# Will this change to a Trainium2 kernel pass its check?

The kernel runs 3 model parts in a row (dinov, qwen, clip) on the 8 cores of one Trainium2 chip. It is written with Tile and Bass and kept as a source tree under src/, which a build step joins into one file. The check builds it, runs it in the instruction-level simulator with the race detector on, and compares the outputs with a reference. The source before the change passes.

## The change

~~~diff
--- a/src/main.py
+++ b/src/main.py
@@ -8,7 +8,8 @@
 from src.dinov.kernel import run as run_dinov
 from src.dinov.plan import plan as plan_dinov
 from src.dinov.common import input_shard_spec as spec_dinov
-from src.qwen.kernel import tile_qwen25_bias_two_layers_t640_kernel as run_qwen
+from src.qwen.kernel import run as run_qwen
+from src.qwen.plan import plan as plan_qwen
 from src.qwen.kernel import input_shard_spec as spec_qwen
 from src.clip.main import tile_clip_text_quick_two_layers_t640_kernel as run_clip
 from src.clip.main import input_shard_spec as spec_clip
@@ -40,13 +41,13 @@
     return x
 def tile_stack_dinov_qwen_clip_kernel(tc, ins, outs):
     exchange = Exchange(tc)
-    for i, (name, run, spec, shape) in enumerate(LAYERS):
-        mine = {k[len(name) + 1 :]: v for k, v in ins.items() if k.startswith(name + "_")}
-        if i:
-            mine["x"] = hand_on(tc, name, outs[i - 1], shape, spec().get("x"))
-            run(tc, mine, [outs[i]])
-        else:
-            with contextlib.ExitStack() as stack:
-                arena = Arena(tc, stack, [consts.plan(), plan_dinov()])
-                run(tc, arena.layers[name], exchange, consts.Consts(tc.nc, arena.layers["shared"]), mine, outs[i])
+    mine = {name: {k[len(name) + 1 :]: v for k, v in ins.items() if k.startswith(name + "_")} for name, *_ in LAYERS}
+    with contextlib.ExitStack() as stack:
+        arena = Arena(tc, stack, [consts.plan(), plan_dinov(), plan_qwen()])
+        shared = consts.Consts(tc.nc, arena.layers["shared"])
+        run_dinov(tc, arena.layers["dinov"], exchange, shared, mine["dinov"], outs[0])
+        mine["qwen"]["x"] = hand_on(tc, "qwen", outs[0], LAYERS[1][3], None)
+        run_qwen(tc, arena.layers["qwen"], exchange, shared, mine["qwen"], outs[1])
+    mine["clip"]["x"] = hand_on(tc, "clip", outs[1], LAYERS[2][3], None)
+    run_clip(tc, mine["clip"], [outs[2]])
 
--- a/src/qwen/attn.py
+++ b/src/qwen/attn.py
@@ -1,6 +1,7 @@
 from types import SimpleNamespace
+from src.common.consts import EPS
 from src.qwen.common import (
-    ACTF, ALU, BF16, CHUNKS, CT, D, E, EPS, F32, HQ, KT, NEG, N_CORES, OT, P, PT, ROWS, RP, RT, SCALE, T,
+    ACTF, ALU, BF16, CHUNKS, CT, D, E, F32, HQ, KT, NEG, N_CORES, OT, P, PT, ROWS, RP, RT, SCALE, T,
 )
 from src.qwen.sched import Need
 from src.qwen.comm import gather_h2, kv_exchange, kv_slots
@@ -12,16 +13,16 @@
 HEAT_TURN, HEAT_MIX = 3, 2
 def rstd_by_table(cx, name, total, n):
     nc = cx.nc
-    r = cx.work.tile([total.shape[0], n], F32, name=name, tag="rstd", bufs=2)
+    r = cx.tile("rstd", [total.shape[0], n], F32, name)
     nc.scalar.activation(out=r[:], in_=total, func=ACTF.Ln, scale=1.0 / D, bias=cx.eps[:total.shape[0], 0:1])
     nc.scalar.activation(out=r[:], in_=r[:], func=ACTF.Exp, scale=-0.5)
     return r[:]
 def rstd_by_pow(cx, name, total):
     nc = cx.nc
-    r = cx.work.tile([OT, 2], F32, name=name, tag="rcol", bufs=2)
+    r = cx.tile("rcol", [OT, 2], F32, name)
     nc.vector.tensor_scalar(out=r[:, 0:1], in0=total, scalar1=1.0 / D, scalar2=EPS, op0=ALU.mult, op1=ALU.add)
     nc.gpsimd.tensor_tensor(out=r[:, 1:2], in0=r[:, 0:1], in1=cx.mhalf[:], op=ALU.pow)
-    dg = cx.work.tile([OT, OT], F32, name=name + "_d", tag="rdiag", bufs=2)
+    dg = cx.tile("rdiag", [OT, OT], F32, name + "_d")
     nc.vector.tensor_scalar_mul(dg[:], cx.ident32[:OT, :OT], r[:, 1:2])
     yield 0, 1500
     ps = cx.bank(name + "_b", F32, 1, 0)
@@ -31,8 +32,8 @@
 def first_norm(cx, ch):
     nc = cx.nc
     xin = cx.xin[ch]
-    sq = cx.wts.tile([PT, D], BF16, name=f"sq{ch}", tag=f"wd{2 + ch}")
-    r = cx.work.tile([PT, 4], F32, name=f"r0_{ch}", tag="r0", bufs=2)
+    sq = cx.tile(f"sq{ch}", [PT, D], BF16)
+    r = cx.tile("r0", [PT, 4], F32, f"r0_{ch}")
     nc.scalar.activation(out=sq[:], in_=xin[:], func=ACTF.Square, accum_out=r[:, 0:1])
     nc.scalar.activation(out=r[:, 1:2], in_=r[:, 0:1], func=ACTF.Ln, scale=1.0 / D, bias=cx.eps[:PT])
     nc.scalar.activation(out=r[:, 2:3], in_=r[:, 1:2], func=ACTF.Exp, scale=-0.5)
@@ -42,12 +43,12 @@
         mm = nc.tensor.transpose(xps[:, k * PT:(k + 1) * PT], xin[:, k:D:KT], cx.ident[:PT, :PT])
     passed(cx, ("x", 0, ch, 0), mm)
     view = xps[:, :KT * PT].rearrange("p (k t) -> p k t", t=PT)
-    h1 = cx.work.tile([P, KT, PT], BF16, name=f"h1_0_{ch}", tag="h1", bufs=2)
+    h1 = cx.tile("h1", [P, KT, PT], BF16, f"h1_0_{ch}")
     for ks in (slice(0, 6), slice(6, 12)):
         nc.vector.tensor_tensor(out=h1[:, ks], in0=view[:, ks], in1=cx.gpk[:, ks].unsqueeze(2).to_broadcast([P, 6, PT]), op=ALU.mult)
     yield 1000, 300
-    tables = cx.work.tile([P, 3, PT], F32, name=f"tab{ch}", tag="tab", bufs=2)
-    inv = cx.work.tile([P, PT], BF16, name=f"inv{ch}", tag="inv", bufs=2)
+    tables = cx.tile("tab", [P, 3, PT], F32, f"tab{ch}")
+    inv = cx.tile("inv", [P, PT], BF16, f"inv{ch}")
     def finish():
         ps = cx.bank(f"ps_r{ch}", F32, 0, 0)
         for i in (1, 0):
@@ -67,7 +68,7 @@
     yield 400, 0
 def rstd_of(cx, x, name, by_table):
     nc = cx.nc
-    sq = cx.work.tile([P, KT, OT], BF16, name=name + "_sq", tag="osend", bufs=2)
+    sq = cx.tile("osend", [P, KT, OT], BF16, name + "_sq")
     nc.scalar.activation(out=sq[:], in_=x[:], func=ACTF.Square)
     yield 0, 800
     ps = cx.bank(name + "_ps", F32, 0 if by_table else 1, 0)
@@ -84,7 +85,7 @@
 def scaled(cx, out, x, r, gain, ks):
     nc = cx.nc
     n = ks.stop - ks.start
-    t = cx.work.tile([P, KT, OT], F32, name="nrm", tag="nrm", bufs=1)
+    t = cx.tile("nrm", [P, KT, OT], F32)
     nc.vector.tensor_tensor(out=t[:, ks], in0=x[:, ks], in1=r.unsqueeze(1).to_broadcast([P, n, OT]), op=ALU.mult)
     nc.vector.tensor_tensor(out=out, in0=t[:, ks], in1=gain[:, ks].unsqueeze(2).to_broadcast([P, n, OT]), op=ALU.mult)
 def later_norm(cx, l, ch):
@@ -101,7 +102,7 @@
     half = E // 2
     shape = [half, heads, PT]
     cos, sin = tables[:, 0].unsqueeze(1), tables[:, 1].unsqueeze(1)
-    a, b = (cx.work.tile([P, heads, PT], F32, name=n, tag=f"{n}{heads}", bufs=1) for n in ("ropea", "ropeb"))
+    a, b = (cx.tile(f"{n}{heads}", [P, heads, PT], F32, n) for n in ("ropea", "ropeb"))
     nc.vector.tensor_tensor(out=b[:half], in0=src[half:], in1=sin[half:].to_broadcast(shape), op=ALU.mult)
     nc.vector.tensor_tensor(out=b[half:], in0=src[:half], in1=sin[:half].to_broadcast(shape), op=ALU.mult)
     nc.vector.tensor_tensor(out=a[:], in0=src, in1=cos.to_broadcast([P, heads, PT]), op=ALU.mult)
@@ -131,7 +132,7 @@
     cx.drv.post("kv", l, ch, wait=WAIT_KV if l else 5000)
 def queries(cx, l, ch):
     nc, w, h1 = cx.nc, cx.w[l], cx.h1[ch]
-    qT = cx.work.tile([P, HQ, PT], BF16, name=f"qT{l}_{ch}", tag="qT", bufs=2)
+    qT = cx.tile("qT", [P, HQ, PT], BF16, f"qT{l}_{ch}")
     cx.qT[ch] = qT[:].rearrange("p h t -> p (h t)")
     for part in range(2):
         ps = cx.bank(f"ps_q{l}_{ch}_{part}", F32, l, ch)
@@ -156,24 +157,24 @@
         self.keys = self.n * CT
         self.blocks = [(at, min(P, self.keys - at)) for at in range(0, self.keys, P)]
         self.full = sum(size == P for at, size in self.blocks)
-        self.pT = cx.work.tile([P, T // P, ROWS], BF16, name=f"pT{l}_{ch}", tag="pT", bufs=1)
+        self.pT = cx.tile("pT", [P, T // P, ROWS], BF16, f"pT{l}_{ch}")
         self.p, self.top, self.max_of, self.s = {}, {}, {}, None
     def score(self, r):
         cx, nc, l, ch, n = self.cx, self.cx.nc, self.l, self.ch, self.n
         if n > 1 or r % 2 == 0:
-            self.s = cx.score.tile([P, CHUNKS, 512], F32, name=f"ps_s{l}_{ch}_{r}", tag="s")
+            self.s = cx.psum("s", [P, CHUNKS, 512], F32, f"ps_s{l}_{ch}_{r}")
         s = self.s if n > 1 else self.s[:, r % 2:r % 2 + 1]
         for c in range(n):
             mm = nc.tensor.matmul(s[:RP, c, :CT], cx.qT[ch][:, r * RP:(r + 1) * RP], cx.kT[:, c * CT:(c + 1) * CT], start=True, stop=True)
         passed(cx, ("s", l, ch, r), mm)
         mask = cx.mask[:, 0:r + 2:r + 1, :] if n > 1 else cx.mask[:, 1 + r:2 + r, :]
-        sm = cx.work.tile([RP, CHUNKS, CT], F32, name=f"sm{l}_{ch}_{r}", tag="sm", bufs=2)
-        self.top[r] = top = cx.work.tile([RP, 4], F32, name=f"top{l}_{ch}_{r}", tag="top", bufs=4)
+        sm = cx.tile("sm", [RP, CHUNKS, CT], F32, f"sm{l}_{ch}_{r}")
+        self.top[r] = top = cx.tile("top", [RP, 4], F32, f"top{l}_{ch}_{r}")
         if n == 1 and r % 2:
             cx.tc.declare_no_dep(mm.ins, self.max_of[r - 1].ins.name, reason="the two score tiles are on banks of their own")
         self.max_of[r] = nc.vector.tensor_tensor_reduce(out=sm[:, :n], in0=s[:RP, :n, :CT], in1=mask, scale=-SCALE, scalar=-2 * NEG,
                                        op0=ALU.add, op1=ALU.min, accum_out=top[:, 0:1])
-        self.p[r] = p = cx.work.tile([RP, T], BF16, name=f"p{l}_{ch}_{r}", tag="p", bufs=2)
+        self.p[r] = p = cx.tile("p", [RP, T], BF16, f"p{l}_{ch}_{r}")
         nc.scalar.activation(out=p[:, :self.keys], in_=sm[:, :n].rearrange("p c t -> p (c t)"), func=ACTF.Exp,
                              bias=top[:, 0:1], scale=-1.0, accum_out=top[:, 1:2])
     def normalize(self, r):
@@ -224,14 +225,14 @@
     ps = cx.bank(f"ps_mix{l}_{ch}", F32, l, ch)
     for b, (at, size) in enumerate(blocks):
         nc.tensor.matmul(ps[:, :ROWS], cx.v[:size, b, :], sx.pT[:size, b, :], start=b == 0, stop=b == len(blocks) - 1)
-    mix = cx.work.tile([P, HQ, PT], BF16, name=f"mix{l}_{ch}", tag="mix", bufs=2)
+    mix = cx.tile("mix", [P, HQ, PT], BF16, f"mix{l}_{ch}")
     nc.scalar.copy(mix[:].rearrange("p h t -> p (h t)"), ps[:, :ROWS])
     cx.mix[ch] = mix
     heat(cx, HEAT_MIX)
     yield 246 * len(blocks), 700
 def project(cx, l, ch):
     nc, w, mix = cx.nc, cx.w[l], cx.mix[ch]
-    send = cx.work.tile([P, KT, OT], BF16, name=f"osend{l}_{ch}", tag="osend", bufs=2)
+    send = cx.tile("osend", [P, KT, OT], BF16, f"osend{l}_{ch}")
     recv = cx.orecv[ch]
     x = cx.x[ch]
     for i in range(2):
@@ -251,7 +252,7 @@
 def ffn_input(cx, l, ch, by_table=False):
     r = yield from rstd_of(cx, cx.x[ch], f"n2_{l}_{ch}", by_table)
     n = cx.split[ch]
-    h2 = cx.work.tile([P, n, KT // n, OT], BF16, name=f"h2_{l}_{ch}", tag="h2", bufs=2)
+    h2 = cx.tile("h2", [P, n, KT // n, OT], BF16, f"h2_{l}_{ch}")
     every = cx.h2in[ch]
     for i in range(n):
         scaled(cx, h2[:, i], cx.x[ch], r, g_m(cx, l), slice(i * KT // n, (i + 1) * KT // n))
@@ -259,11 +260,11 @@
     cx.h2[ch] = lambda k: every[:, k * n // KT, :, k % (KT // n), :]
 def landing(cx, l, ch, pair):
     n = cx.split[ch] = 3 if l == ch == 0 else 1
-    cx.orecv[ch] = cx.work.tile([P, KT, OT], BF16, name=f"orecv{l}_{ch}", tag="orecv", bufs=2)
-    cx.h2in[ch] = cx.big.tile([P, n, N_CORES, KT // n, OT], BF16, name=f"h2all{l}_{ch}", tag="h2all", bufs=2)
+    cx.orecv[ch] = cx.tile("orecv", [P, KT, OT], BF16, f"orecv{l}_{ch}")
+    cx.h2in[ch] = cx.tile("h2all", [P, n, N_CORES, KT // n, OT], BF16, f"h2all{l}_{ch}")
     outs = [*kv_slots(cx, ch), cx.orecv[ch][:], *(cx.h2in[ch][:, i] for i in range(n))]
     if pair:
-        cx.h1in[ch] = cx.work.tile([P, 2, KT, OT], BF16, name=f"h1_{l}_{ch}", tag="h1", bufs=2)
+        cx.h1in[ch] = cx.tile("h1", [P, 2, KT, OT], BF16, f"h1_{l}_{ch}")
         outs.append(cx.h1in[ch][:, 1])
     return outs, 2 + n + pair
 def chain(cx, l, ch):
--- a/src/qwen/common.py
+++ b/src/qwen/common.py
@@ -17,7 +17,6 @@
 F = 8960 // N_CORES
 FT = 9
 SCALE = 0.088388348
-EPS = 1e-6
 NEG = -1.0e37
 def fw(m):
     return min(P, F - m * P)
--- a/src/qwen/ffn.py
+++ b/src/qwen/ffn.py
@@ -12,7 +12,7 @@
     return lambda k: t[:, k, at:at + fw(m)]
 def gate_up(cx, l, ch):
     nc, w, h2 = cx.nc, cx.w[l], cx.h2[ch]
-    hid = cx.big.tile([P, FT, CT], BF16, name=f"hid{l}_{ch}", tag="hid", bufs=1)
+    hid = cx.tile("hid", [P, FT, CT], BF16, f"hid{l}_{ch}")
     parts = range(KT // QUANTUM)
     both = ("gate", "up")
     order = [(m, which, part) for m in range(FT) for which in both for part in parts]
@@ -22,14 +22,14 @@
     for m, which, part in order:
         n, cols = fw(m), tile_cols(w, which, m)
         if part == 0:
-            banks[m, which] = cx.ffn.tile([P, 512], F32, name=f"ps_{which}{l}_{ch}_{m}", tag="f")
+            banks[m, which] = cx.psum("f", [P, 512], F32, f"ps_{which}{l}_{ch}_{m}")
         ps = banks[m, which][:n, :CT]
         for k in range(part * QUANTUM, (part + 1) * QUANTUM):
             mm = nc.tensor.matmul(ps, cols(k), h2(k), start=k == 0, stop=k == KT - 1)
             if k == 0 and which == "gate":
                 passed(cx, ("g", l, ch, m), mm)
         if part == parts[-1] and which == "gate":
-            th = ths[m] = cx.work.tile([P, CT], F32, name="th", tag="th", bufs=2)
+            th = ths[m] = cx.tile("th", [P, CT], F32)
             nc.scalar.activation(out=th[:n], in_=ps, func=ACTF.Tanh, scale=0.5)
             nc.vector.tensor_scalar(out=th[:n], in0=th[:n], scalar1=0.5, scalar2=0.5, op0=ALU.mult, op1=ALU.add)
             nc.vector.tensor_tensor(out=th[:n], in0=th[:n], in1=ps, op=ALU.mult)
@@ -43,13 +43,13 @@
     yin = cx.yin[ch]
     take = add_piece if l + 1 < LAYERS else finish_piece
     for i, (lo, hi) in enumerate(PIECES):
-        send = cx.big.tile([P, N_CORES, hi - lo, OT], BF16, name=f"ysend{l}_{ch}_{lo}", tag="ysend", bufs=2)
+        send = cx.tile("ysend", [P, N_CORES, hi - lo, OT], BF16, f"ysend{l}_{ch}_{lo}")
         for m in range(lo, hi):
             if solo:
                 solo_down_tile(cx, l, ch, m, send, m - lo)
                 yield FT * 164, 0
                 continue
-            ps = cx.ffn.tile([P, 512], F32, name=f"ps_y{l}_{ch}_{m}", tag="f")
+            ps = cx.psum("f", [P, 512], F32, f"ps_y{l}_{ch}_{m}")
             for k in range(FT):
                 n = last if k == FT - 1 else P
                 mm = nc.tensor.matmul(ps[:, :CT], w.down[m // 3][:n, k, (m % 3) * P:(m % 3 + 1) * P], hid[:n, k, :],
@@ -63,7 +63,7 @@
         scatter_y(cx, yin[i], send[:])
         cx.drv.spawn(take(cx, l, ch, i, yin[i]), rank=0, wait=FIRST_WAIT if l == ch == 0 and hi == KT else 5200)
 def y_landing(cx, l, ch):
-    whole = cx.big.tile([P, N_CORES * KT * OT], BF16, name=f"yrecv{l}_{ch}", tag="yrecv", bufs=1)
+    whole = cx.tile("yrecv", [P, N_CORES * KT * OT], BF16, f"yrecv{l}_{ch}")
     cx.yin[ch] = []
     for lo, hi in PIECES:
         part = whole[:, N_CORES * lo * OT:N_CORES * hi * OT]
@@ -74,7 +74,7 @@
     lo, hi = PIECES[i]
     n = (hi - lo) * OT
     flat = recv.rearrange("p r m t -> p r (m t)")
-    s = cx.work.tile([P, 4, n], F32, name="ysum", tag="ysum", bufs=1)
+    s = cx.tile("ysum", [P, 4, n], F32)
     nc.vector.tensor_tensor(out=s[:], in0=flat[:, 0:4], in1=flat[:, 4:8], op=ALU.add)
     nc.vector.tensor_tensor(out=s[:, 0:2], in0=s[:, 0:2], in1=s[:, 2:4], op=ALU.add)
     nc.vector.tensor_tensor(out=s[:, 0], in0=s[:, 0], in1=s[:, 1], op=ALU.add)
@@ -85,17 +85,16 @@
     if PIECES[i][1] == KT:
         cx.drv.post("y", l, ch, wait=3200)
     yield 0, 0
-OUT_PARTS = ("wo0", "wo1", "wq00", "wq01")
 OUT_GROUPS = (((0, 1, 2, 3),), ((0,), (1,), (2, 3)))
 def out_landing(cx):
-    tiles = [cx.wts.tile([P, N_CORES, (hi - lo) * P], BF16, name=f"every{lo}", tag=tag) for tag, (lo, hi) in zip(OUT_PARTS, PIECES)]
+    tiles = [cx.tile(f"every{lo}", [P, N_CORES, (hi - lo) * P], BF16) for lo, hi in PIECES]
     cx.every = [[t[at:at + OT] for t in tiles] for at in (0, 64)]
     return [t[:, 1:] for half in cx.every for t in half], sum(len(g) for g in OUT_GROUPS)
 def finish_piece(cx, l, ch, i, recv):
     nc = cx.nc
     lo, hi = PIECES[i]
     group = next(g for g in OUT_GROUPS[ch] if i in g)
-    xb = cx.work.tile([P, hi - lo, OT], BF16, name=f"xb{ch}_{i}", tag="xb", bufs=4)
+    xb = cx.tile("xb", [P, hi - lo, OT], BF16, f"xb{ch}_{i}")
     sum_piece(cx, ch, i, recv, out=xb[:].rearrange("p m t -> p (m t)"))
     yield 0, 0 if ch and hi == KT else 2000
     yield Need("out link")
@@ -115,7 +114,7 @@
             if core.rank == 0:
                 for j in group:
                     cols = slice(PIECES[j][0] * P, PIECES[j][1] * P)
-                    out = cx.outs[0][ch * CT:(ch + 1) * CT, cols].rearrange("(r t) d -> t r d", t=OT)
+                    out = cx.out[ch * CT:(ch + 1) * CT, cols].rearrange("(r t) d -> t r d", t=OT)
                     nc.sync.dma_start(out=out, in_=cx.every[ch][j])
     if hi == KT:
         cx.drv.post("out", ch, wait=4000)
--- a/src/qwen/kernel.py
+++ b/src/qwen/kernel.py
@@ -1,10 +1,8 @@
 from types import SimpleNamespace
-import concourse.bass as bass
 from concourse import mybir
-from src.qwen.common import CHUNKS, ENG, F32, LAYERS, P
+from src.qwen.common import CHUNKS, ENG, F32, LAYERS, OT, P, PT
 from src.qwen.sched import Driver, Need
-from src.common.exchange import Exchange
-from src.qwen.setup import alloc, consts, identity, load_params, load_positions, load_rope, load_x, params, rope_tables
+from src.qwen.setup import alloc, zero_fills, load_params, load_positions, load_rope, load_x, params, rope_tables
 from src.qwen.prefetch import load_kv, plan
 from src.qwen.attn import chain, landing
 from src.qwen.ffn import down, gate_up, out_landing, y_landing
@@ -53,12 +51,12 @@
 def heat(cx, n, cols=512):
     if not cx.early or not n:
         return
-    junk = cx.ffn.tile([P, 512], F32, name=f"junk{cx.nc.next_id()}", tag="f")
+    junk = cx.psum("f", [P, 512], F32, f"junk{cx.nc.next_id()}")
     for _ in range(n):
         cx.nc.tensor.matmul(junk[:, :cols], cx.ones[:], cx.ones[:, 0:1].to_broadcast([P, cols]), start=True, stop=True)
 def bank(cx, name, dt, l, ch):
-    pool, tag = (cx.ffn, "f") if cx.early and l == ch == 0 else (cx.att, "m")
-    return pool.tile([P, 2048 // mybir.dt.size(dt)], dt, name=name, tag=tag)
+    slot = "f" if cx.early and l == ch == 0 else "m"
+    return cx.psum(slot, [P, 2048 // mybir.dt.size(dt)], dt, name)
 def after_setup(cx):
     rope_tables(cx)
     yield 200, 0
@@ -70,11 +68,13 @@
     yield Need(*event)
     yield from gen
 ARRIVALS = {("wkv", 0): 6000, ("wkv", 1): 12300, ("wq", 0): 11300, ("wq", 1): 13800, ("wq", 2): 16000, ("wq", 3): 18500}
-def context(tc, ins, outs):
-    cx = SimpleNamespace(tc=tc, nc=tc.nc, ins=ins, outs=outs)
+def context(tc, tiles, exchange, consts, ins, out):
+    cx = SimpleNamespace(tc=tc, nc=tc.nc, ins=ins, out=out, tile=tiles.tile, psum=tiles.bank)
+    cx.ident, cx.ones, cx.ones32, cx.eps = consts.ident, consts.ones, consts.ones_f, consts.eps
+    cx.ident32, cx.mhalf = consts.ident_f[0:PT, 0:PT], consts.minus_half[0:OT]
     cx.early = True
     cx.drv = Driver(idle=lambda now, until: warm(cx, now, until))
-    cx.exchange = Exchange(tc)
+    cx.exchange = exchange
     cx.plan, cx.loads, cx.lanes = plan(), [], []
     cx.sets = []
     cx.w = [SimpleNamespace(q={}, gate=[], up=[], down=[]) for _ in range(LAYERS)]
@@ -82,28 +82,18 @@
         setattr(cx, name, {})
     cx.bank = lambda *args: bank(cx, *args)
     return cx
-def tile_qwen25_bias_two_layers_t640_kernel(tc, ins, outs):
+def run(tc, tiles, exchange, consts, ins, out):
     nc = tc.nc
-    cx = context(tc, ins, outs)
-    with (
-        tc.tile_pool(name="keep", bufs=1) as cx.keep,
-        tc.tile_pool(name="wts", bufs=1) as cx.wts,
-        tc.tile_pool(name="work", bufs=1) as cx.work,
-        tc.tile_pool(name="big", bufs=1) as cx.big,
-        tc.tile_pool(name="ffn", bufs=4, space=bass.MemoryType.PSUM) as cx.ffn,
-        tc.psum_pool(name="score", bufs=1) as cx.score,
-        tc.psum_pool(name="att", bufs=2) as cx.att,
-        tc.manual_schedule(engines={ENG.PE, ENG.Activation, ENG.DVE, ENG.Pool}),
-    ):
+    cx = context(tc, tiles, exchange, consts, ins, out)
+    with tc.manual_schedule(engines={ENG.PE, ENG.Activation, ENG.DVE, ENG.Pool}):
         alloc(cx)
         load_x(cx, 0)
         load_kv(cx, 0)
         load_rope(cx)
         nc.scalar.preload_act_table_set("natural_log_exp_and_others")
-        identity(cx)
+        zero_fills(cx)
         load_params(cx)
         load_positions(cx)
-        consts(cx)
         relink(cx, *(landing(cx, 0, ch, pair=False) for ch in range(CHUNKS)))
         cx.drv.expect(ARRIVALS)
         cx.drv.spawn(after_setup(cx), rank=0, wait=6400)
--- /dev/null
+++ b/src/qwen/plan.py
@@ -0,0 +1,33 @@
+from src.common.arena import Plan
+def plan():
+    p = Plan("qwen")
+    at = p.row(
+        "kept", "down:passes", mask=3200, kT=1280, vT=1280, v=1280, prm=192, gpk=32, rope=640, pos=64, prows=256
+    )
+    at = p.row(at, "down:last", x0=1920, x1=1920)
+    p.row(
+        at, "chains:passes", rstd=(160, 2), r0=(32, 2), inv=(160, 2), top=(32, 4), rcol=(32, 2), rdiag=(160, 2),
+        ropea1=320, ropeb1=320,
+    )
+    at = p.row("early", "chains:last", xb=(320, 4))
+    p.row(at, "chains:passes", sm=(2560, 2), pT=4800, ropea3=960)
+    at = p.row("queue", "down:passes", wk=3072, wv=3072, wq10=4608, wq11=4608)
+    p.row(at, "last:start", every8=4096)
+    p.row(at + 4608, "last:start", every10=4096)
+    at = p.row(at, "down:passes", wq00=4608, wq01=4608)
+    p.row(at, "down:last", wgate0=6144, wup0=6144)
+    at = p.row("late", "chains:last", hid=5760, h2all=(7680, 2), yrecv=7680, ysend=(2560, 2), ysum=2560)
+    p.row(at, "chains:passes", h2=(960, 2))
+    at = p.row("wide", "chains:passes", h1=(1920, 2), tab=(960, 2), qT=(960, 2), nrm=1920)
+    p.row(at, "last:start", every0=8192)
+    p.row(at + 9216, "last:start", every4=8192)
+    at = p.row(at, "down:passes", wo0=9216, wo1=9216)
+    for i, slots in enumerate((dict(xin0=3072), dict(xin1=3072), dict(sq0=3072, cs=1024), dict(sq1=3072, brow=2048))):
+        p.row(at + 6912 * i, "down:chains", **slots)
+    at = p.row(at, "passes:last", wd0=6912, wd1=6912, wd2=6912, wd3=6912)
+    p.row(at, "chains:last", wgate1=6144, wup1=6144, wgate4=2304, wup4=2304)
+    at = p.row("right", "chains:last", wgate2=6144, wup2=6144, wgate3=6144, wup3=6144, th=(1280, 2))
+    p.row(at, "chains:passes", orecv=(960, 2), ropeb3=960, p=(1280, 2), mix=(960, 2), osend=(960, 2))
+    p.banks(0, "chains:last", f=(1, 4), s=2, m=(1, 2))
+    return p
+
--- a/src/qwen/prefetch.py
+++ b/src/qwen/prefetch.py
@@ -23,14 +23,14 @@
     cx.loads.append(section)
 def load_kv(cx, l, anchor=None):
     w = cx.w[l]
-    w.kv = [cx.wts.tile([P, KT, E], BF16, name=f"w{i}{l}", tag=f"w{i}") for i in "kv"]
+    w.kv = [cx.tile(f"w{i}", [P, KT, E], BF16, f"w{i}{l}") for i in "kv"]
     for i, t in zip("kv", w.kv):
         load(cx, t, [(t[:], by_row(cx, f"w_{i}", l))], anchor, window=4 if l else None)
 def load_q(cx, l, parts, anchor=None):
     w = cx.w[l]
     for part in parts:
         for half in range(2):
-            t = cx.wts.tile([P, KT // 2, 3 * E], BF16, name=f"wq{l}_{part}{half}", tag=f"wq{part}{half}")
+            t = cx.tile(f"wq{part}{half}", [P, KT // 2, 3 * E], BF16, f"wq{l}_{part}{half}")
             src = by_row(cx, "w_q", l)[:, half * 6:half * 6 + 6, part * 3 * E:(part + 1) * 3 * E]
             load(cx, t, [(t[:, k:k + 3], src[:, k:k + 3]) for k in (0, 3)], anchor, window=4 if l else None)
             w.q[part, half] = t
@@ -38,7 +38,7 @@
     w = cx.w[l]
     w.o = []
     for i in range(2):
-        t = cx.wts.tile([P, HQ, D // 2], BF16, name=f"wo{l}_{i}", tag=f"wo{i}")
+        t = cx.tile(f"wo{i}", [P, HQ, D // 2], BF16, f"wo{l}_{i}")
         src = by_row(cx, "w_o", l)[:, :, i * D // 2:(i + 1) * D // 2]
         load(cx, t, [(t[:, h:h + 2], src[:, h:h + 2]) for h in range(0, HQ, 2)], anchor, window=4 if l else None)
         w.o.append(t)
@@ -46,7 +46,7 @@
     w = cx.w[l]
     cols = slice(2 * i * P, min(F, (2 * i + 2) * P))
     for name in ("gate", "up"):
-        t = cx.wts.tile([P, KT, cols.stop - cols.start], BF16, name=f"w{name}{l}_{i}", tag=f"w{name}{i}")
+        t = cx.tile(f"w{name}{i}", [P, KT, cols.stop - cols.start], BF16, f"w{name}{l}_{i}")
         src = by_row(cx, f"w_{name}", l)[:, :, cols]
         load(cx, t, [(t[:, k:k + 6], src[:, k:k + 6]) for k in (0, 6)], anchor, window=None if l == i == 0 else 4)
         getattr(w, name).append(t)
@@ -54,7 +54,7 @@
     w, src = cx.w[l], cx.ins["w_down"][l]
     full = (FT - 1) * P
     cols = slice(i * 3 * P, (i + 1) * 3 * P)
-    t = cx.wts.tile([P, FT, 3 * P], BF16, name=f"wd{l}_{i}", tag=f"wd{i}")
+    t = cx.tile(f"wd{i}", [P, FT, 3 * P], BF16, f"wd{l}_{i}")
     rows = src[:full, cols].rearrange("(k p) n -> p k n", p=P)
     load(cx, t, [(t[:, k:k + 4, :], rows[:, k:k + 4]) for k in (0, 4)] + [(t[:F - full, FT - 1, :], src[full:, cols])], anchor)
     w.down.append(t)
--- a/src/qwen/setup.py
+++ b/src/qwen/setup.py
@@ -1,8 +1,7 @@
 import numpy as np
-from concourse.masks import make_identity
 from src.common.topology import arms
 from src.qwen.common import (
-    ALU, BF16, CHUNKS, CT, D, E, ENG, EPS, F32, HQ, KT, LAYERS, NEG, N_CORES, OT, P, PT, RP, RT, SYNC, T,
+    ALU, BF16, CHUNKS, CT, D, E, ENG, F32, HQ, KT, LAYERS, NEG, N_CORES, OT, P, PT, RP, RT, SYNC, T,
 )
 def position_table():
     table = np.zeros((N_CORES, RP, RT + N_CORES), np.float32)
@@ -15,29 +14,22 @@
             table[c, :, RT + b] = OT * (c ^ b)
     return table
 def alloc(cx):
-    pool = cx.keep
-    cx.ident = pool.tile([P, P], BF16, name="ident")
-    cx.ones = pool.tile([P, P], BF16, name="ones")
-    cx.ident32 = pool.tile([PT, PT], F32, name="ident32")
-    cx.ones32 = pool.tile([PT, P], F32, name="ones32")
-    cx.mhalf = pool.tile([OT, 1], F32, name="mhalf")
-    cx.eps = pool.tile([P, 1], F32, name="eps")
-    cx.prm = pool.tile([P, 2 * LAYERS * KT], F32, name="prm")
-    cx.gpk = pool.tile([P, KT], BF16, name="gpk")
-    cx.brow = cx.big.tile([P, (HQ + 2) * E], BF16, name="brow", tag="hid", bufs=1)
-    cx.rope = pool.tile([P, CHUNKS, 2, PT], BF16, name="rope")
-    cx.mask = pool.tile([RP, 1 + RT, CT], BF16, name="mask")
-    cx.kT = pool.tile([P, T], BF16, name="kT")
-    cx.vT = pool.tile([P, T], BF16, name="vT")
-    cx.v = pool.tile([P, T // P, E], BF16, name="v")
-    cx.cs = pool.tile([PT, CHUNKS, 4, E // 2], BF16, name="cs")
-    cx.pos = pool.tile([RP, RT + N_CORES], F32, name="pos")
-    cx.rows = pool.tile([P, P], BF16, name="prows")
-    cx.x = [pool.tile([P, KT, OT], F32, name=f"x{ch}") for ch in range(CHUNKS)]
+    cx.prm = cx.tile("prm", [P, 2 * LAYERS * KT], F32)
+    cx.gpk = cx.tile("gpk", [P, KT], BF16)
+    cx.brow = cx.tile("brow", [P, (HQ + 2) * E], BF16)
+    cx.rope = cx.tile("rope", [P, CHUNKS, 2, PT], BF16)
+    cx.mask = cx.tile("mask", [RP, 1 + RT, CT], BF16)
+    cx.kT = cx.tile("kT", [P, T], BF16)
+    cx.vT = cx.tile("vT", [P, T], BF16)
+    cx.v = cx.tile("v", [P, T // P, E], BF16)
+    cx.cs = cx.tile("cs", [PT, CHUNKS, 4, E // 2], BF16)
+    cx.pos = cx.tile("pos", [RP, RT + N_CORES], F32)
+    cx.rows = cx.tile("prows", [P, P], BF16)
+    cx.x = [cx.tile(f"x{ch}", [P, KT, OT], F32) for ch in range(CHUNKS)]
 def load_x(cx, ch, anchor=None):
     nc, tc = cx.nc, cx.tc
     rows = cx.ins["x"].rearrange("(h t) d -> t h d", h=CHUNKS)
-    cx.xin[ch] = cx.wts.tile([PT, D], BF16, name=f"xin{ch}", tag=f"wd{ch}")
+    cx.xin[ch] = cx.tile(f"xin{ch}", [PT, D], BF16)
     for core in arms(tc, ENG.SP):
         for here, there in sides(core):
             inst = nc.sync.dma_start(out=cx.xin[ch][here, :], in_=rows[there, ch, :])
@@ -76,20 +68,12 @@
     return cx.prm[:, l * KT:(l + 1) * KT]
 def g_m(cx, l):
     return cx.prm[:, (LAYERS + l) * KT:(LAYERS + l + 1) * KT]
-def identity(cx):
+def zero_fills(cx):
     nc = cx.nc
-    make_identity(nc, cx.ident[:])
     nc.vector.memset(cx.brow[:], 0.0)
-    nc.vector.memset(cx.ones[:], 1.0)
     nc.vector.memset(cx.rows[64:, :], 0.0)
-def consts(cx):
-    nc = cx.nc
-    nc.vector.memset(cx.eps[:], EPS)
-    nc.vector.memset(cx.ones32[:], 1.0)
-    nc.vector.memset(cx.mhalf[:], -0.5)
     nc.vector.memset(cx.mask[:, 0, :], 0.0)
     nc.vector.memset(cx.v[:], 0.0)
-    nc.vector.tensor_copy(cx.ident32[:], cx.ident[:PT, :PT])
 def params(cx):
     nc = cx.nc
     ps = cx.bank("ps_prm", BF16, 0, 1)
@@ -110,7 +94,7 @@
     nc.vector.tensor_scalar_mul(cx.rope[half:, :, 1], view[half:, :, 1], -1.0)
 def masks(cx):
     nc = cx.nc
-    both = cx.work.tile([RP, 2, N_CORES, OT], F32, name="steps", tag="sm", bufs=2)
+    both = cx.tile("sm", [RP, 2, N_CORES, OT], F32, "steps")
     step, keys = both[:, 0], both[:, 1]
     nc.gpsimd.iota(step, pattern=[[0, N_CORES], [1, OT]], base=0, channel_multiplier=0, allow_small_or_imprecise_dtypes=True)
     nc.vector.tensor_tensor(out=keys, in0=step, in1=cx.pos[:, RT:].unsqueeze(2).to_broadcast([RP, N_CORES, OT]), op=ALU.add)
--- a/src/qwen/solo.py
+++ b/src/qwen/solo.py
@@ -9,11 +9,11 @@
 def solo_gate_up(cx, l, ch):
     nc, w = cx.nc, cx.w[l]
     h2, gathered = cx.h2[ch], cx.h2in[ch]
-    hid = cx.hid[ch] = cx.big.tile([P, FT, CT], BF16, name=f"hid{l}_{ch}", tag="hid", bufs=1)
+    hid = cx.hid[ch] = cx.tile("hid", [P, FT, CT], BF16, f"hid{l}_{ch}")
     for m in range(FT):
         n = fw(m)
-        th = cx.work.tile([P, CT], F32, name="th", tag="th", bufs=2)
-        banks = [cx.ffn.tile([P, 512], F32, name=f"ps_{which}{l}_{ch}_{m}", tag="f") for which in ("gate", "up")]
+        th = cx.tile("th", [P, CT], F32)
+        banks = [cx.psum("f", [P, 512], F32, f"ps_{which}{l}_{ch}_{m}") for which in ("gate", "up")]
         gate, up = (bank[:n, :CT] for bank in banks)
         summed, bent, out = semaphores(cx)
         reads = [w.gate[m // 2], w.up[m // 2], gathered]
@@ -38,7 +38,7 @@
     last = F - (FT - 1) * P
     cols = slice(m % 3 * P, (m % 3 + 1) * P)
     summed, _, out = semaphores(cx)
-    ps = cx.ffn.tile([P, 512], F32, name=f"ps_y{l}_{ch}_{m}", tag="f")
+    ps = cx.psum("f", [P, 512], F32, f"ps_y{l}_{ch}_{m}")
     with cx.tc.tile_critical(name=f"down{l}_{ch}_{m}", done={(summed, 1): [hid, w], (out, 1): [ps, send]}):
         for k in range(FT):
             n = last if k == FT - 1 else P
~~~

## Review

The diff moves every qwen tile from Tile pools into slots of src.common.arena's Plan and hands in the shared constants. This look asks where the Arena, Plan, row and banks definitions stand, and who uses them.

~~~text
$ grep -rnE 'class Arena|class Plan|def (row|banks|tile|bank|plan|hand_on)\b|Consts|minus_half|ident_f|ones_f|EPS|\.eps\b' src
src/qwen/common.py:20:EPS = 1e-6
src/qwen/setup.py:5:    ALU, BF16, CHUNKS, CT, D, E, ENG, EPS, F32, HQ, KT, LAYERS, NEG, N_CORES, OT, P, PT, RP, RT, SYNC, T,
src/qwen/setup.py:24:    cx.eps = pool.tile([P, 1], F32, name="eps")
src/qwen/setup.py:87:    nc.vector.memset(cx.eps[:], EPS)
src/qwen/attn.py:3:    ACTF, ALU, BF16, CHUNKS, CT, D, E, EPS, F32, HQ, KT, NEG, N_CORES, OT, P, PT, ROWS, RP, RT, SCALE, T,
src/qwen/attn.py:16:    nc.scalar.activation(out=r[:], in_=total, func=ACTF.Ln, scale=1.0 / D, bias=cx.eps[:total.shape[0], 0:1])
src/qwen/attn.py:22:    nc.vector.tensor_scalar(out=r[:, 0:1], in0=total, scalar1=1.0 / D, scalar2=EPS, op0=ALU.mult, op1=ALU.add)
src/qwen/attn.py:37:    nc.scalar.activation(out=r[:, 1:2], in_=r[:, 0:1], func=ACTF.Ln, scale=1.0 / D, bias=cx.eps[:PT])
src/qwen/prefetch.py:61:def plan():
src/qwen/kernel.py:59:def bank(cx, name, dt, l, ch):
src/main.py:23:def hand_on(tc, name, y, shape, spec):
src/main.py:51:                run(tc, arena.layers[name], exchange, consts.Consts(tc.nc, arena.layers["shared"]), mine, outs[i])
src/common/arena.py:32:class Plan:
src/common/arena.py:35:    def row(self, at, life, **slots):
src/common/arena.py:37:    def banks(self, at, life, **slots):
src/common/arena.py:61:    def tile(self, slot, shape, dtype, name=None):
src/common/arena.py:63:    def bank(self, slot, shape, dtype, name=None):
src/common/arena.py:65:class Arena:
src/common/consts.py:3:EPS = 1e-6
src/common/consts.py:4:def plan():
src/common/consts.py:6:    p.row("shared", "ln1:rest", ident=256, ident_f=512, ones=256, ones_f=512, eps=32, minus_half=32)
src/common/consts.py:8:class Consts:
src/common/consts.py:12:        self.ident_f, self.ones_f = (tiles.tile(n, [P, P], F32) for n in ("ident_f", "ones_f"))
src/common/consts.py:13:        self.eps, self.minus_half = (tiles.tile(n, [P, 1], F32) for n in ("eps", "minus_half"))
src/common/consts.py:16:        nc.gpsimd.memset(self.ident_f[:], 0.0)
src/common/consts.py:18:            out=self.ident_f[:],
src/common/consts.py:19:            in_=self.ident_f[:],
src/common/consts.py:26:        nc.gpsimd.tensor_copy(self.ident[:], self.ident_f[:])
src/common/consts.py:27:        nc.vector.memset(self.eps[:], EPS)
src/common/consts.py:29:        nc.vector.memset(self.ones_f[:], 1.0)
src/common/consts.py:30:        nc.vector.memset(self.minus_half[:], -0.5)
src/clip/common.py:28:EPS = 1e-05
src/clip/common.py:76:    def tile(self, name, shape, dtype):
src/clip/common.py:87:    def bank(self, tag, shape, dtype=F32):
src/clip/norm.py:4:from src.clip.common import ACTF, ALU, BF16, DIM, EPS, F32, GROUP, MT, P, bcast
src/clip/norm.py:51:    nc.vector.tensor_scalar(var[:], ps[:], 1.0 / DIM, EPS, op0=ALU.mult, op1=ALU.add)
src/clip/setup.py:3:from src.clip.common import ACTF, ALU, BF16, BLK, CHUNKS, DIES, DIM, EPS, F32, FT, GROUP, HD, LAYERS, MASKED, MT, P
src/clip/setup.py:118:    nc.vector.tensor_scalar(var[0:n, :], mv[0:n, 1:2], EPS, None, op0=ALU.add)
src/dinov/common.py:43:        self.ident, self.ident_f, self.ones, self.ones_f, self.eps = c.ident, c.ident_f, c.ones, c.ones_f, c.eps
src/dinov/guard.py:37:        self.k.nc.tensor.transpose(self.bank[0:6, 0:P], self.k.top[:], self.k.ident_f[:])
(47 lines in all)
~~~

The definitions stand in src/common/arena.py (Plan line 32, Arena line 65) and src/common/consts.py, whose shared row has life ln1:rest. This look, taken from that grep, asks how a row is placed, what a life means, and which STAGES order "last:start" or "down:chains" names.

~~~text
$ cat -n src/common/arena.py | sed -n '1,80p'
1	import math
2	from concourse import mybir
3	from src.common.names import P
4	STAGES = (
5	    "ln1", "attend", "oproj", "gates", "down",
6	    "chains", "passes", "last",
7	    "start", "rest",
8	)
9	BANK_BYTES = 2048
10	SIZES = {
11	    "shared": 1600,
12	    "kept": 12544,
13	    "small": 1376,
14	    "early": 12288,
15	    "queue": 36864,
16	    "late": 38656,
17	    "wide": 72640,
18	    "right": 36864,
19	}
20	AREAS, END = {}, 0
21	for _name, _size in SIZES.items():
22	    AREAS[_name] = END
23	    END += _size
24	class Slot:
25	    def __init__(self, start, size, bufs, life):
26	        first, _, last = life.partition(":")
27	        self.start, self.size, self.bufs, self.end = start, size, bufs, start + size * bufs
28	        self.first, self.last = STAGES.index(first), STAGES.index(last or first)
29	    def meets(self, other):
30	        bytes_meet = self.start < other.end and other.start < self.end
31	        return bytes_meet and self.first <= other.last and other.first <= self.last
32	class Plan:
33	    def __init__(self, layer):
34	        self.layer, self.sbuf, self.psum = layer, {}, {}
35	    def row(self, at, life, **slots):
36	        return self._row(self.sbuf, AREAS.get(at, at), life, slots)
37	    def banks(self, at, life, **slots):
38	        return self._row(self.psum, at, life, slots)
39	    def _row(self, space, at, life, slots):
40	        for name, size in slots.items():
41	            assert name not in space, f"{self.layer}: slot {name} is planned twice"
42	            size, bufs = size if isinstance(size, tuple) else (size, 1)
43	            space[name] = Slot(at, size, bufs, life)
44	            at = space[name].end
45	        return at
46	def check(plans, space, end):
47	    slots = [(f"{p.layer}.{name}", s) for p in plans for name, s in getattr(p, space).items()]
48	    for i, (name, s) in enumerate(slots):
49	        assert s.end <= end, f"{space}: {name} ends at {s.end}, behind {end}"
50	        for other, o in slots[:i]:
51	            assert not s.meets(o), f"{space}: {name} ({s.start}-{s.end}) and {other} ({o.start}-{o.end}) meet"
52	class Tiles:
53	    def __init__(self, arena, plan):
54	        self.arena, self.plan = arena, plan
55	    def _tile(self, pool, space, unit, slot, shape, dtype, name):
56	        s = space[slot]
57	        size = math.prod(shape[1:]) * mybir.dt.size(dtype)
58	        assert shape[0] <= P and size <= s.size * unit, f"{self.plan.layer}.{slot}: {shape} needs {size} bytes"
59	        tag = f"{self.plan.layer}_{slot}"
60	        return pool.tile(shape, dtype, name=name or tag, tag=tag, bufs=s.bufs, offset=s.start * unit)
61	    def tile(self, slot, shape, dtype, name=None):
62	        return self._tile(self.arena.sbuf, self.plan.sbuf, 1, slot, shape, dtype, name)
63	    def bank(self, slot, shape, dtype, name=None):
64	        return self._tile(self.arena.psum, self.plan.psum, BANK_BYTES, slot, shape, dtype, name)
65	class Arena:
66	    def __init__(self, tc, stack, plans):
67	        check(plans, "sbuf", END)
68	        check(plans, "psum", 8)
69	        self.sbuf = stack.enter_context(tc.sbuf_pool(name="sbuf", bufs=1, reuse_waits="tile"))
70	        self.psum = stack.enter_context(tc.psum_pool(name="psum", bufs=1, reuse_waits="tile"))
71	        self.layers = {p.layer: Tiles(self, p) for p in plans}
~~~

Lines 24-51 and 60 show that a stage only enters the overlap assertion, while byte placement comes from offset=s.start * unit; lines 69-70 open the pools with reuse_waits="tile". From the diff's alloc, zero_fills and rope hunks, this look asks who writes and reads brow, cs, prows, pos, v and mask in setup.py.

~~~text
$ cat -n src/qwen/setup.py | sed -n '36,115p'
36	    cx.x = [pool.tile([P, KT, OT], F32, name=f"x{ch}") for ch in range(CHUNKS)]
37	def load_x(cx, ch, anchor=None):
38	    nc, tc = cx.nc, cx.tc
39	    rows = cx.ins["x"].rearrange("(h t) d -> t h d", h=CHUNKS)
40	    cx.xin[ch] = cx.wts.tile([PT, D], BF16, name=f"xin{ch}", tag=f"wd{ch}")
41	    for core in arms(tc, ENG.SP):
42	        for here, there in sides(core):
43	            inst = nc.sync.dma_start(out=cx.xin[ch][here, :], in_=rows[there, ch, :])
44	            if anchor is not None:
45	                tc.add_manual_dep(inst.ins, anchor.ins.name, SYNC, reason="behind the first chunk's loads")
46	def sides(core):
47	    c = core.rank
48	    return [(slice(i * OT, (i + 1) * OT), slice(who * OT, (who + 1) * OT)) for i, who in enumerate((c, c ^ 1))]
49	def load_rope(cx):
50	    nc, tc = cx.nc, cx.tc
51	    nc.scalar.dma_start(out=cx.gpk[:], in_=cx.ins["g_a"][0].rearrange("(p k) -> p k", k=KT))
52	    cos, sin = (cx.ins[name].rearrange("(h t) d -> t h d", h=CHUNKS) for name in ("cos", "sin"))
53	    for core in arms(tc, ENG.Activation):
54	        for here, there in sides(core):
55	            nc.scalar.dma_start(out=cx.cs[here, :, 0, :], in_=cos[there, :, :])
56	            nc.scalar.dma_start(out=cx.cs[here, :, 2, :], in_=sin[there, :, :])
57	def load_positions(cx):
58	    nc, tc = cx.nc, cx.tc
59	    pos = nc.inline_tensor(position_table(), name="positions")
60	    for core in arms(tc, ENG.Pool):
61	        nc.gpsimd.dma_start(out=cx.pos[:], in_=pos[core.rank])
62	B_Q = 2 * LAYERS * KT
63	B_K = B_Q + LAYERS * HQ
64	B_V = B_K + LAYERS
65	def load_params(cx):
66	    nc = cx.nc
67	    at = 0
68	    for name in ("b_k", "b_v", "b_q"):
69	        row = cx.ins[name][0:1, :]
70	        nc.gpsimd.dma_start(out=cx.brow[0:1, at:at + row.shape[1]], in_=row)
71	        at += row.shape[1]
72	    for name, at in (("b_k", B_K), ("b_v", B_V), ("b_q", B_Q), ("g_m", LAYERS * KT), ("g_a", 0)):
73	        src = cx.ins[name].rearrange("l (k p) -> (l k) p", p=P)
74	        nc.gpsimd.dma_start(out=cx.rows[at:at + src.shape[0], :], in_=src)
75	def g_a(cx, l):
76	    return cx.prm[:, l * KT:(l + 1) * KT]
77	def g_m(cx, l):
78	    return cx.prm[:, (LAYERS + l) * KT:(LAYERS + l + 1) * KT]
79	def identity(cx):
80	    nc = cx.nc
81	    make_identity(nc, cx.ident[:])
82	    nc.vector.memset(cx.brow[:], 0.0)
83	    nc.vector.memset(cx.ones[:], 1.0)
84	    nc.vector.memset(cx.rows[64:, :], 0.0)
85	def consts(cx):
86	    nc = cx.nc
87	    nc.vector.memset(cx.eps[:], EPS)
88	    nc.vector.memset(cx.ones32[:], 1.0)
89	    nc.vector.memset(cx.mhalf[:], -0.5)
90	    nc.vector.memset(cx.mask[:, 0, :], 0.0)
91	    nc.vector.memset(cx.v[:], 0.0)
92	    nc.vector.tensor_copy(cx.ident32[:], cx.ident[:PT, :PT])
93	def params(cx):
94	    nc = cx.nc
95	    ps = cx.bank("ps_prm", BF16, 0, 1)
96	    nc.tensor.transpose(ps[:, :B_Q], cx.rows[:B_Q, :], cx.ident[:B_Q, :B_Q])
97	    nc.vector.tensor_copy(cx.prm[:], ps[:, :B_Q])
98	def rope_tables(cx):
99	    nc = cx.nc
100	    half = E // 2
101	    both = cx.cs[:].rearrange("p c (i j) e -> p c i j e", i=2)
102	    nc.vector.tensor_copy(both[:, :, :, 1], both[:, :, :, 0])
103	    ps = cx.bank("ps_rope", BF16, 0, 1)
104	    view = ps[:, :2 * CHUNKS * PT].rearrange("p (c i t) -> p c i t", c=CHUNKS, i=2)
105	    for ch in range(CHUNKS):
106	        for i in range(2):
107	            nc.tensor.transpose(view[:, ch, i], cx.cs[:, ch, 2 * i:2 * i + 2, :].rearrange("p a e -> p (a e)"), cx.ident[:PT, :PT])
108	    nc.vector.tensor_copy(cx.rope[:, :, 0], view[:, :, 0])
109	    nc.vector.tensor_copy(cx.rope[:half, :, 1], view[:half, :, 1])
110	    nc.vector.tensor_scalar_mul(cx.rope[half:, :, 1], view[half:, :, 1], -1.0)
111	def masks(cx):
112	    nc = cx.nc
113	    both = cx.work.tile([RP, 2, N_CORES, OT], F32, name="steps", tag="sm", bufs=2)
114	    step, keys = both[:, 0], both[:, 1]
115	    nc.gpsimd.iota(step, pattern=[[0, N_CORES], [1, OT]], base=0, channel_multiplier=0, allow_small_or_imprecise_dtypes=True)
~~~

Arena lines 69-70 open its pools with reuse_waits="tile" and line 60 gives pool.tile an offset. This look, from those lines, asks where lib/concourse defines reuse_waits and how a tile at a given offset waits for earlier overlapping tiles.

~~~text
$ grep -rnE reuse_waits lib/concourse
(library or docs, not printed)
~~~

The setup lines show DMAs filling brow and prows on gpsimd, and rope_tables and params reading cs and prows. The reuse_waits search pointed to tile_rust.pyi lines 787-815, tile_pool_deps_rust.pyi line 20 and mybir.pyi line 1304. From the diff's changed slots, this look asks who reads brow, rows, mhalf, ones32, xin and cs anywhere in src/qwen.

~~~text
$ grep -rnE 'brow\b|cx\.rows|mhalf|ones32|ident32|cx\.xin|cx\.cs\b|biases|cx\.keep|cx\.work|cx\.big\b|cx\.wts|outs\b|OUT_PARTS' src/qwen
src/qwen/setup.py:18:    pool = cx.keep
src/qwen/setup.py:21:    cx.ident32 = pool.tile([PT, PT], F32, name="ident32")
src/qwen/setup.py:22:    cx.ones32 = pool.tile([PT, P], F32, name="ones32")
src/qwen/setup.py:23:    cx.mhalf = pool.tile([OT, 1], F32, name="mhalf")
src/qwen/setup.py:27:    cx.brow = cx.big.tile([P, (HQ + 2) * E], BF16, name="brow", tag="hid", bufs=1)
src/qwen/setup.py:33:    cx.cs = pool.tile([PT, CHUNKS, 4, E // 2], BF16, name="cs")
src/qwen/setup.py:35:    cx.rows = pool.tile([P, P], BF16, name="prows")
src/qwen/setup.py:40:    cx.xin[ch] = cx.wts.tile([PT, D], BF16, name=f"xin{ch}", tag=f"wd{ch}")
src/qwen/setup.py:43:            inst = nc.sync.dma_start(out=cx.xin[ch][here, :], in_=rows[there, ch, :])
src/qwen/setup.py:55:            nc.scalar.dma_start(out=cx.cs[here, :, 0, :], in_=cos[there, :, :])
src/qwen/setup.py:56:            nc.scalar.dma_start(out=cx.cs[here, :, 2, :], in_=sin[there, :, :])
src/qwen/setup.py:70:        nc.gpsimd.dma_start(out=cx.brow[0:1, at:at + row.shape[1]], in_=row)
src/qwen/setup.py:74:        nc.gpsimd.dma_start(out=cx.rows[at:at + src.shape[0], :], in_=src)
src/qwen/setup.py:82:    nc.vector.memset(cx.brow[:], 0.0)
src/qwen/setup.py:84:    nc.vector.memset(cx.rows[64:, :], 0.0)
src/qwen/setup.py:88:    nc.vector.memset(cx.ones32[:], 1.0)
src/qwen/setup.py:89:    nc.vector.memset(cx.mhalf[:], -0.5)
src/qwen/setup.py:92:    nc.vector.tensor_copy(cx.ident32[:], cx.ident[:PT, :PT])
src/qwen/setup.py:96:    nc.tensor.transpose(ps[:, :B_Q], cx.rows[:B_Q, :], cx.ident[:B_Q, :B_Q])
src/qwen/setup.py:101:    both = cx.cs[:].rearrange("p c (i j) e -> p c i j e", i=2)
src/qwen/setup.py:107:            nc.tensor.transpose(view[:, ch, i], cx.cs[:, ch, 2 * i:2 * i + 2, :].rearrange("p a e -> p (a e)"), cx.ident[:PT, :PT])
src/qwen/setup.py:113:    both = cx.work.tile([RP, 2, N_CORES, OT], F32, name="steps", tag="sm", bufs=2)
src/qwen/attn.py:15:    r = cx.work.tile([total.shape[0], n], F32, name=name, tag="rstd", bufs=2)
src/qwen/attn.py:21:    r = cx.work.tile([OT, 2], F32, name=name, tag="rcol", bufs=2)
src/qwen/attn.py:23:    nc.gpsimd.tensor_tensor(out=r[:, 1:2], in0=r[:, 0:1], in1=cx.mhalf[:], op=ALU.pow)
src/qwen/attn.py:24:    dg = cx.work.tile([OT, OT], F32, name=name + "_d", tag="rdiag", bufs=2)
src/qwen/attn.py:25:    nc.vector.tensor_scalar_mul(dg[:], cx.ident32[:OT, :OT], r[:, 1:2])
src/qwen/attn.py:28:    nc.tensor.matmul(ps[:, :OT], cx.ones32[:OT], dg[:], start=True, stop=True)
src/qwen/attn.py:33:    xin = cx.xin[ch]
src/qwen/attn.py:34:    sq = cx.wts.tile([PT, D], BF16, name=f"sq{ch}", tag=f"wd{2 + ch}")
src/qwen/attn.py:35:    r = cx.work.tile([PT, 4], F32, name=f"r0_{ch}", tag="r0", bufs=2)
src/qwen/attn.py:45:    h1 = cx.work.tile([P, KT, PT], BF16, name=f"h1_0_{ch}", tag="h1", bufs=2)
src/qwen/attn.py:49:    tables = cx.work.tile([P, 3, PT], F32, name=f"tab{ch}", tag="tab", bufs=2)
src/qwen/attn.py:50:    inv = cx.work.tile([P, PT], BF16, name=f"inv{ch}", tag="inv", bufs=2)
src/qwen/attn.py:54:            nc.tensor.matmul(ps[:, i * PT:(i + 1) * PT], r[:, 2 + i:3 + i].to_broadcast([PT, P]), cx.ident32[:], start=True, stop=True)
src/qwen/attn.py:59:    bias = {name: (cx.brow[:, i * E:(i + 1) * E], inv[:]) for i, name in enumerate(order)}
src/qwen/attn.py:65:        nc.tensor.transpose(ps[:, k * OT:(k + 1) * OT], cx.xin[ch][:OT, k * P:(k + 1) * P], cx.ident[:OT, :OT])
src/qwen/attn.py:70:    sq = cx.work.tile([P, KT, OT], BF16, name=name + "_sq", tag="osend", bufs=2)
src/qwen/attn.py:87:    t = cx.work.tile([P, KT, OT], F32, name="nrm", tag="nrm", bufs=1)
src/qwen/attn.py:96:    whole = lambda i: (cx.rows[:], cx.ident[:, i:i + 1].to_broadcast([P, PT]))
(80 lines in all)
~~~

The reuse_waits search pointed to lib/concourse/tile_rust.pyi lines 787-815, whose text is still unread. This look, following from arena.py lines 69-70, asks how a pool with reuse_waits="tile" orders a new tile after older tiles on the same bytes.

~~~text
$ cat -n lib/concourse/tile_rust.pyi | sed -n '775,854p'
(library or docs, not printed)
~~~

Lines 59 and 96 of attn.py build the brow and whole-row bias operands; the stub lists reuse_waits without its rule. Hazards: brow and cs now lie under wd3 and wd2 instead of hid and keep; landings may overlay dinov bytes; one Exchange object is shared; hand_on lost its spec. From the diff's prefetch hunks, this look asks when wd3 and wd2 loads are traced.

~~~text
$ cat -n src/qwen/prefetch.py | sed -n '1,80p'
1	import concourse.tile as tile
2	from src.qwen.common import BF16, D, E, F, FT, HQ, KT, P, SYNC
3	from src.qwen.setup import load_x
4	def by_row(cx, name, l):
5	    if l == 0 and name in ("w_q", "w_k", "w_v"):
6	        return cx.ins[name][l].rearrange("(p k) n -> p k n", k=KT)
7	    return cx.ins[name][l].rearrange("(k p) n -> p k n", p=P)
8	LANES = 12
9	def load(cx, tile, parts, anchor=None, window=4):
10	    nc, tc = cx.nc, cx.tc
11	    lane = len(cx.loads) % LANES
12	    if lane == len(cx.lanes):
13	        cx.lanes.append(tc.alloc_semaphore(f"weights{lane}"))
14	    sem = cx.lanes[lane]
15	    with tc.tile_critical(name=f"load{len(cx.loads)}", done={(sem, 16 * len(parts)): [tile]}) as section:
16	        for out, in_ in parts:
17	            nc.sync.dma_start(out=out, in_=in_).then_inc(sem, 16)
18	    behind = [anchor.ins.name] if anchor is not None else []
19	    if window and len(cx.loads) >= window:
20	        behind.append(cx.loads[-window].name)
21	    for name in behind:
22	        tc.add_manual_dep(section, name, SYNC, reason="weight load pacing")
23	    cx.loads.append(section)
24	def load_kv(cx, l, anchor=None):
25	    w = cx.w[l]
26	    w.kv = [cx.wts.tile([P, KT, E], BF16, name=f"w{i}{l}", tag=f"w{i}") for i in "kv"]
27	    for i, t in zip("kv", w.kv):
28	        load(cx, t, [(t[:], by_row(cx, f"w_{i}", l))], anchor, window=4 if l else None)
29	def load_q(cx, l, parts, anchor=None):
30	    w = cx.w[l]
31	    for part in parts:
32	        for half in range(2):
33	            t = cx.wts.tile([P, KT // 2, 3 * E], BF16, name=f"wq{l}_{part}{half}", tag=f"wq{part}{half}")
34	            src = by_row(cx, "w_q", l)[:, half * 6:half * 6 + 6, part * 3 * E:(part + 1) * 3 * E]
35	            load(cx, t, [(t[:, k:k + 3], src[:, k:k + 3]) for k in (0, 3)], anchor, window=4 if l else None)
36	            w.q[part, half] = t
37	def load_o(cx, l, anchor=None):
38	    w = cx.w[l]
39	    w.o = []
40	    for i in range(2):
41	        t = cx.wts.tile([P, HQ, D // 2], BF16, name=f"wo{l}_{i}", tag=f"wo{i}")
42	        src = by_row(cx, "w_o", l)[:, :, i * D // 2:(i + 1) * D // 2]
43	        load(cx, t, [(t[:, h:h + 2], src[:, h:h + 2]) for h in range(0, HQ, 2)], anchor, window=4 if l else None)
44	        w.o.append(t)
45	def load_gate_up(cx, l, i, anchor=None):
46	    w = cx.w[l]
47	    cols = slice(2 * i * P, min(F, (2 * i + 2) * P))
48	    for name in ("gate", "up"):
49	        t = cx.wts.tile([P, KT, cols.stop - cols.start], BF16, name=f"w{name}{l}_{i}", tag=f"w{name}{i}")
50	        src = by_row(cx, f"w_{name}", l)[:, :, cols]
51	        load(cx, t, [(t[:, k:k + 6], src[:, k:k + 6]) for k in (0, 6)], anchor, window=None if l == i == 0 else 4)
52	        getattr(w, name).append(t)
53	def load_down(cx, l, i, anchor=None):
54	    w, src = cx.w[l], cx.ins["w_down"][l]
55	    full = (FT - 1) * P
56	    cols = slice(i * 3 * P, (i + 1) * 3 * P)
57	    t = cx.wts.tile([P, FT, 3 * P], BF16, name=f"wd{l}_{i}", tag=f"wd{i}")
58	    rows = src[:full, cols].rearrange("(k p) n -> p k n", p=P)
59	    load(cx, t, [(t[:, k:k + 4, :], rows[:, k:k + 4]) for k in (0, 4)] + [(t[:F - full, FT - 1, :], src[full:, cols])], anchor)
60	    w.down.append(t)
61	def plan():
62	    p = {}
63	    def at(anchor, *loads):
64	        p.setdefault(anchor, []).extend(loads)
65	    at(("x", 0, 0, 0), (load_x, 1), (load_q, 0, (0, 1)))
66	    at(("q", 0, 0, 1), (load_o, 0), (load_gate_up, 0, 0))
67	    at(("g", 0, 0, 0), *((load_gate_up, 0, i) for i in range(1, 5)))
68	    at(("g", 0, 0, 3), *((load_down, 0, i) for i in range(4)))
69	    at(("g", 0, 0, 6), (load_kv, 1), (load_q, 1, (0, 1)))
70	    at(("g", 0, 1, 1), (load_o, 1))
71	    at(("s", 1, 0, 0), *((load_gate_up, 1, i) for i in range(3)))
72	    at(("g", 1, 0, 1), (load_gate_up, 1, 3), (load_gate_up, 1, 4))
73	    at(("s", 1, 1, 0), *((load_down, 1, i) for i in range(4)))
74	    return p
75	def passed(cx, anchor, inst):
76	    cx.drv.log.append((cx.drv.now, anchor, inst.ins.name))
77	    for job, *args in cx.plan.pop(anchor, ()):
78	        job(cx, *args, anchor=inst)
~~~

Line 68 traces the wd loads at ("g",0,0,3), inside gate_up, after the hid tile that formerly displaced brow, so wd3 displaces it later. From the diff's Arena list, which adds plan_qwen beside plan_dinov, this look asks whether a dinov slot living through down shares bytes or banks with qwen's down slots, which arena.py line 51 would refuse.

~~~text
$ cat -n src/dinov/plan.py | sed -n '1,60p'
1	from src.common.arena import Plan
2	def plan():
3	    p = Plan("dinov")
4	    at = p.row("kept", "ln1:gates", x2=6912, gotA=2304, gotB=2304)
5	    p.row(at, "ln1:attend", zeros=1024)
6	    p.row(
7	        "small", "ln1:down", bias_qkv=32, ga=64, ba=32, head_rows=32, safe=32, scale=32, top=32, judge_tmp=128,
8	        any_unsafe=32, vec_rows=256, ffn_rows=256, vec=384, bo_ls=64,
9	    )
10	    p.row("early", "ln1:down", w0=12288)
11	    p.row("queue", "ln1:gates", w1=12288, w2=12288, w3=12288)
12	    p.row("right", "ln1:oproj", woA=24576, woB=12288)
13	    p.row("right", "gates:down", w8=12288, w9=12288, w10=12288)
14	    at = p.row(
15	        "late", "ln1:attend", h=27648, w_qkv=13824, q01=2304, k01=2304, qk2=2304, kq2=2304, v=3584, mix=3456,
16	        mixA=2304, mixB=2304, inv=96, own_x=6144, ls_row=3072, mix_exact=3456,
17	    )
18	    p.row(
19	        at, "ln1", xt0=3072, xt1=3072, xt2=3072, xt3=3072, xt4=3072, ln1_row=6144, bias_row=1152,
20	        sq_q01=2304, sq_k01=2304, sq_qk2=2304, stats=(96, 2), mv=(32, 2), rstd=(32, 2), xn=(3072, 2),
21	    )
22	    at = p.row(at, "attend", exp0=2048, exp1=2048, exp2=2048, exp3=2048, exp4=2048, exp5=2048)
23	    p.row(
24	        at, "attend", x_q=6912, x_k=6912, x_joined=3072, x_top=32, x_shift=32, x_prob=2304, x_total=32,
25	        x_probT=2304, x_inv=32, x_unsafe=32,
26	    )
27	    p.row(
28	        "late", "oproj:down", hid=9216, hid_got=9216, x2h=6912, rows0=1024, rows1=1024, rows2=1024, rows3=1024,
29	        rows4=512, rows5=512, every0=4096, every1=2048, every2=2048,
30	    )
31	    p.row(
32	        "wide", "oproj:gates", h2all=6912, w4=12288, w5=12288, w6=12288, w7=12288, xb=1728, c=3456,
33	        rstd2=288, act=(1152, 3),
34	    )
35	    p.row("wide", "down", y=(288, 3))
36	    p.banks(0, "ln1", turned0=1, turned1=1, pq01=(1, 2), pk01=(1, 2), pqk2=(1, 2))
37	    p.banks(0, "attend", score0=2, score1=2, acc=3, side=1)
38	    p.banks(0, "oproj:gates", b0=1, b1=1, b2=1, b3=1, b4=1, b5=1, b6=1, b7=1)
39	    p.banks(0, "down", down=(1, 5), turned=(1, 2))
40	    return p
~~~

No plan overlap results: dinov's down slots (small, early, right, late, the first 864 bytes of wide) meet no qwen down slot, since qwen's slots there begin at chains or behind wide 9600. From the diff's kernel.py hunks, this look asks how relink and run announce landings and what exchange calls the shared Exchange then receives.

~~~text
$ cat -n src/qwen/kernel.py | sed -n '10,72p'
10	from src.qwen.ffn import down, gate_up, out_landing, y_landing
11	from src.qwen.solo import solo_gate_up
12	def input_shard_spec():
13	    every = ("core_a", "core_b", "hbm")
14	    return {
15	        "w_q": (None, None, "hbm"),
16	        "w_k": (None, None, "hbm"),
17	        "w_v": (None, None, "hbm"),
18	        "b_q": (None, "hbm"),
19	        "b_k": (None, "hbm"),
20	        "b_v": (None, "hbm"),
21	        "w_o": (None, "hbm", None),
22	        "w_gate": (None, None, every),
23	        "w_up": (None, None, every),
24	        "w_down": (None, every, None),
25	    }
26	def relink(cx, *landings):
27	    cx.exchange.open([ap for outs, n in landings for ap in outs], sum(n for outs, n in landings))
28	def main(cx):
29	    drv = cx.drv
30	    steps = [(l, ch) for l in range(LAYERS) for ch in range(CHUNKS)]
31	    for i, (l, ch) in enumerate(steps):
32	        yield Need("h2", l, ch)
33	        if i == 0:
34	            cx.early = False
35	            cx.nc.scalar.preload_act_table_set("exp_and_others")
36	        cx.exchange.settle()
37	        solo = i + 1 == len(steps)
38	        yield from (solo_gate_up if solo else gate_up)(cx, l, ch)
39	        if i == 0:
40	            yield Need("sent", 0, 1)
41	            relink(cx, y_landing(cx, l, ch))
42	        yield from down(cx, l, ch, solo)
43	        if l + 1 < LAYERS:
44	            yield Need("h2", *steps[i + 1])
45	            relink(cx, landing(cx, l + 1, ch, pair=True), y_landing(cx, *steps[i + 1]))
46	            drv.spawn(after(("y", l, ch), chain(cx, l + 1, ch)), rank=1)
47	        elif ch == 0:
48	            yield Need("h2", *steps[i + 1])
49	            relink(cx, y_landing(cx, *steps[i + 1]), out_landing(cx))
50	            drv.post("out link")
51	def warm(cx, now, until):
52	    heat(cx, int((until - now) * 0.85 / 213), 256)
53	def heat(cx, n, cols=512):
54	    if not cx.early or not n:
55	        return
56	    junk = cx.ffn.tile([P, 512], F32, name=f"junk{cx.nc.next_id()}", tag="f")
57	    for _ in range(n):
58	        cx.nc.tensor.matmul(junk[:, :cols], cx.ones[:], cx.ones[:, 0:1].to_broadcast([P, cols]), start=True, stop=True)
59	def bank(cx, name, dt, l, ch):
60	    pool, tag = (cx.ffn, "f") if cx.early and l == ch == 0 else (cx.att, "m")
61	    return pool.tile([P, 2048 // mybir.dt.size(dt)], dt, name=name, tag=tag)
62	def after_setup(cx):
63	    rope_tables(cx)
64	    yield 200, 0
65	    cx.drv.post("rope")
66	    yield 0, 4000
67	    params(cx)
68	    yield 100, 0
69	def after(event, gen):
70	    yield Need(*event)
71	    yield from gen
72	ARRIVALS = {("wkv", 0): 6000, ("wkv", 1): 12300, ("wq", 0): 11300, ("wq", 1): 13800, ("wq", 2): 16000, ("wq", 3): 18500}
~~~

Lines 26-27 pass every landing AP and a count to exchange.open; line 36 settles before each gate_up, and the spec at lines 14-25 has no x, so None equals the old lookup for qwen. From relink and the now shared Exchange, this look asks how open orders landings after dinov's tiles and whether its counts carry over from dinov.

~~~text
$ cat -n src/common/exchange.py | sed -n '1,75p'
1	import concourse.bass as bass
2	from src.common.names import CORES, ENG
3	from src.common.topology import arms, arrivals, by_die, count
4	GROUPS = [list(range(CORES))]
5	class Exchange:
6	    def __init__(self, tc):
7	        self.tc, self.block, self.cc = tc, None, None
8	        self.unsettled = []
9	        self.owed = {}
10	        self.reading = []
11	    def open(self, landing, sems=0, kinds=(), reads=0):
12	        self.close()
13	        landing = [t if isinstance(t, bass.AP) else t[:] for t in landing]
14	        self.block = self.tc.collective(
15	            replica_groups=GROUPS, shared_outs=landing, sems=sems + len(kinds) + reads, alternate_barrier_sems=True
16	        )
17	        self.cc = self.block.__enter__()
18	        slots = list(self.cc.sems)
19	        self.free, self.kinds = slots[:sems], dict(zip(kinds, slots[sems:]))
20	        self.read_sems = slots[sems + len(kinds) :]
21	    def close(self):
22	        self.settle()
23	        self.settle_reads(0)
24	        if self.block:
25	            self.block.__exit__(None, None, None)
26	            self.block = None
27	    def _arrival(self, kind):
28	        return self.kinds[kind] if kind in self.kinds else self.take()
29	    def take(self):
30	        return self.free.pop(0)
31	    def broadcast(self, dst, src, later=False, **pattern):
32	        sem = self._arrival(None)
33	        gain = self.cc.remote_dma_broadcast_einops(dst, src, remote_sem=sem, **pattern)
34	        self.unsettled.append((self.cc, sem, gain, dst))
35	        if not later:
36	            self.settle()
37	    def settle(self):
38	        for cc, sem, gain, dst in self.unsettled:
39	            cc.wait_inc(sem, gain, acquire=[dst])
40	        self.unsettled.clear()
41	    def post(self, moves, landing, kind=None, sem=None, wait=True, then=None, sources=(), narrow=False):
42	        plan = [by_die(rank, moves(rank), narrow) for rank in range(CORES)]
43	        gains, sem, read = arrivals(plan), sem or self._arrival(kind), self._read_slot()
44	        alike = len(set(gains)) == 1 and not then
45	        for core in arms(self.tc, ENG.Pool, *([ENG.SP] if then else [])):
46	            if plan[core.rank]:
47	                self.cc.remote_dma_fused(self._transfers(core, plan[core.rank], sem), local_sem=read)
48	            else:
49	                self.cc.wait_entry_barrier(synchronizes=[])
50	            if wait and not alike:
51	                self._wait_here(core, sem, gains, landing, then)
52	        if read:
53	            (gain,) = {sum(count(engines) for engines, _ in sets) for sets in plan}
54	            self.reading.append((kind, read, gain, list(sources)))
55	        if wait and alike:
56	            self.cc.wait_inc(sem, gains[0], acquire=landing)
57	        if not wait:
58	            owed, there = self.owed.setdefault(sem, ([0] * CORES, []))
59	            owed[:] = [a + b for a, b in zip(owed, gains)]
60	            there += landing
61	    def arrive(self, sem):
62	        gains, landing = self.owed.pop(sem)
63	        for core in arms(self.tc, ENG.Pool):
64	            self._wait_here(core, sem, gains, landing, None)
65	    def _wait_here(self, core, sem, gains, landing, then):
66	        if gains[core.rank]:
67	            self.cc.wait_inc(sem, gains[core.rank], acquire=landing)
68	            if then:
69	                then()
70	    def _transfers(self, core, sets, sem):
71	        return [
72	            bass.RemoteDMATransfer(
73	                dma_engine_mask=engines,
74	                pieces=[([src], [core.dst(ap, r, sem, engines) for r, ap in dsts.items()]) for src, dsts in pieces],
75	            )
~~~

Lines 11-25 show open closing the former block, settling its counts, then entering a new collective with its own semaphores; dinov's closing itself was not shown. From the diff's main.py hunk, which calls hand_on inside the arena with None, this look asks what hand_on does with shape and spec and how it orders outs[0] against its readers.

~~~text
$ cat -n src/main.py | sed -n '1,53p'
1	import contextlib
2	import concourse.bass as bass
3	from concourse import mybir
4	from concourse.kernels.custom_comms import collective
5	from src.common import consts
6	from src.common.arena import Arena
7	from src.common.exchange import Exchange
8	from src.dinov.kernel import run as run_dinov
9	from src.dinov.plan import plan as plan_dinov
10	from src.dinov.common import input_shard_spec as spec_dinov
11	from src.qwen.kernel import tile_qwen25_bias_two_layers_t640_kernel as run_qwen
12	from src.qwen.kernel import input_shard_spec as spec_qwen
13	from src.clip.main import tile_clip_text_quick_two_layers_t640_kernel as run_clip
14	from src.clip.main import input_shard_spec as spec_clip
15	LAYERS = (
16	    ("dinov", run_dinov, spec_dinov, (1152, 1536)),
17	    ("qwen", run_qwen, spec_qwen, (640, 1536)),
18	    ("clip", run_clip, spec_clip, (640, 1280)),
19	)
20	def input_shard_spec():
21	    first = LAYERS[0][0]
22	    return {f"{name}_{k}": v for name, _, spec, _ in LAYERS for k, v in spec().items() if k != "x" or name == first}
23	def hand_on(tc, name, y, shape, spec):
24	    nc, (rows, cols) = tc.nc, shape
25	    mine = nc.dram_tensor(name + "_x_mine", [rows, cols], mybir.dt.bfloat16)
26	    every = nc.dram_tensor(name + "_x_every", [8 * rows, cols], mybir.dt.bfloat16)
27	    nc.sync.dma_start(out=mine[:, :], in_=y[:rows, :cols])
28	    collective(tc, "AllGather", mybir.AluOpType.bypass, [list(range(8))], ins=[mine[:, :]], outs=[every[:, :]])
29	    pid = nc.sync.partition_id()
30	    index = {"core_a": pid // 4, "core_b": pid // 2 % 2, "hbm": pid % 2}
31	    cut = []
32	    for size, axes in zip(shape, spec or (None, None)):
33	        axes = () if axes is None else (axes,) if isinstance(axes, str) else axes
34	        at = 0
35	        for axis in axes:
36	            at = at * 2 + index[axis]
37	        cut.append((size >> len(axes), bass.ds(at * (size >> len(axes)), size >> len(axes)) if axes else slice(0, size)))
38	    x = nc.dram_tensor(name + "_x_in", [cut[0][0], cut[1][0]], mybir.dt.bfloat16)
39	    nc.sync.dma_start(out=x[:, :], in_=every[cut[0][1], cut[1][1]])
40	    return x
41	def tile_stack_dinov_qwen_clip_kernel(tc, ins, outs):
42	    exchange = Exchange(tc)
43	    for i, (name, run, spec, shape) in enumerate(LAYERS):
44	        mine = {k[len(name) + 1 :]: v for k, v in ins.items() if k.startswith(name + "_")}
45	        if i:
46	            mine["x"] = hand_on(tc, name, outs[i - 1], shape, spec().get("x"))
47	            run(tc, mine, [outs[i]])
48	        else:
49	            with contextlib.ExitStack() as stack:
50	                arena = Arena(tc, stack, [consts.plan(), plan_dinov()])
51	                run(tc, arena.layers[name], exchange, consts.Consts(tc.nc, arena.layers["shared"]), mine, outs[i])
~~~

Lines 23-40 show hand_on using DRAM tensors, SP DMAs and an AllGather, with no SBUF tile; None takes x whole. Still open: whether clip's spec shards x, and whether chunk 1 reads brow before wd3 displaces it. From the diff's None arguments and attn.py line 59, this look asks for x specs, driver Needs and posts, and bias uses.

~~~text
$ grep -rnE '"x":|Need\(|drv\.post|exchange\.close|cx\.bias|bias\[|bias = \{|brow\[|cx\.(keep|att|score)\.' src
src/qwen/setup.py:70:        nc.gpsimd.dma_start(out=cx.brow[0:1, at:at + row.shape[1]], in_=row)
src/qwen/setup.py:82:    nc.vector.memset(cx.brow[:], 0.0)
src/qwen/attn.py:59:    bias = {name: (cx.brow[:, i * E:(i + 1) * E], inv[:]) for i, name in enumerate(order)}
src/qwen/attn.py:114:        yield Need("wkv", ch)
src/qwen/attn.py:120:            yield Need("rope")
src/qwen/attn.py:123:        nc.tensor.matmul(ps[i], *h1.bias[what], start=False, stop=True)
src/qwen/attn.py:131:    cx.drv.post("kv", l, ch, wait=WAIT_KV if l else 5000)
src/qwen/attn.py:140:                yield Need("wq", 2 * part + half)
src/qwen/attn.py:149:            nc.tensor.matmul(ps[:, i * PT:(i + 1) * PT], *h1.bias[f"q{part * 3 + i}"], start=False, stop=True, skip_group_check=True)
src/qwen/attn.py:151:        cx.drv.post("qT", l, ch, part, wait=120 + 1800)
src/qwen/attn.py:164:            self.s = cx.score.tile([P, CHUNKS, 512], F32, name=f"ps_s{l}_{ch}_{r}", tag="s")
src/qwen/attn.py:196:    yield Need("kv", l, ch)
src/qwen/attn.py:197:    yield Need("qT", l, ch, 0)
src/qwen/attn.py:215:    yield Need("qT", l, ch, 1)
src/qwen/attn.py:273:        yield Need("sent", 0, 0)
src/qwen/attn.py:282:    cx.drv.post("sent", l, ch)
src/qwen/attn.py:283:    cx.drv.post("h2", l, ch, wait=H2_WAIT if l == ch == 0 else 6000)
src/qwen/ffn.py:86:        cx.drv.post("y", l, ch, wait=3200)
src/qwen/ffn.py:101:    yield Need("out link")
src/qwen/ffn.py:121:        cx.drv.post("out", ch, wait=4000)
src/qwen/kernel.py:32:        yield Need("h2", l, ch)
src/qwen/kernel.py:40:            yield Need("sent", 0, 1)
src/qwen/kernel.py:44:            yield Need("h2", *steps[i + 1])
src/qwen/kernel.py:48:            yield Need("h2", *steps[i + 1])
src/qwen/kernel.py:50:            drv.post("out link")
src/qwen/kernel.py:65:    cx.drv.post("rope")
src/qwen/kernel.py:70:    yield Need(*event)
src/qwen/kernel.py:114:        cx.exchange.close()
src/clip/main.py:108:            k.exchange.close()
src/clip/setup.py:131:            nc.scalar.activation(dst, src, ACTF.Identity, bias=bias[:, m : m + 1], scale=gain[:, m : m + 1])
src/clip/setup.py:134:                dst, src, gain[:, m : m + 1], bias[:, m : m + 1], op0=ALU.mult, op1=ALU.add
src/clip/attention.py:70:        lower = nc.scalar.activation(q[0:HD, 2, :], k.ps[0:HD], ACTF.Identity, bias=bias[0:HD])
src/clip/attention.py:71:        upper = nc.vector.tensor_scalar(kown[0:HD, 2, :], k.ps[HD:P], bias[HD:P], None, op0=ALU.add)
src/clip/attention.py:223:            beside(k, nc.vector.tensor_scalar(dst, src, bias[half], None, op0=ALU.add), k.mark)
src/clip/attention.py:225:            k.mark = nc.scalar.activation(dst, src, ACTF.Identity, bias=bias[half])
src/clip/ffn.py:30:        nc.vector.tensor_tensor(z3, ps[:], bcast(bias[:, at : at + count], 2, n), op=ALU.add)
src/dinov/common.py:52:        "x": ("hbm", None),
src/dinov/kernel.py:102:    k.exchange.close()
~~~

The only "x" spec line in src is dinov/common.py line 52, so None changes nothing for qwen or clip; dinov/kernel.py line 102 and qwen/kernel.py line 114 close the exchange. Brow's bias matmuls stand at attn.py 123 and 149, but their trace position against wd3 was not shown directly. Does the changed kernel pass the check?

## Verdict

1. The change moves qwen's tiles into the Arena shared with dinov, and shares its constants and Exchange.
2. Bytes: dinov/plan.py's down slots occupy small, early, right, late and wide 0-864. Qwen's rows there start at chains; wide's down slots start at 9600. Arena.py line 51 should therefore not fire. Qwen's PSUM starts at chains, and 4+2+2 makes eight banks.
3. Brow and cs are the riskiest moves: brow left hid for wd3's bytes, and cs left keep for wd2's. hid is allocated as gate_up starts; prefetch.py line 68 loads wd later, at ("g",0,0,3), so brow is displaced later than before. Rope_tables reads cs in after_setup. The position of chunk 1's bias matmuls (attn.py 123, 149) was not read, so this closes by comparison with the passing trace and stays partly open. Prows has bytes of its own among qwen slots.
4. Counts: exchange.py open closes the old block and takes the semaphores of the block it then opens; dinov line 102 and qwen line 114 close it.
5. hand_on: the grep shows an x spec in dinov alone, so None keeps the value; it uses DRAM.
6. Constants: eps stays 1e-6, minus_half -0.5, and the slices keep the old shapes.
7. Open: the library's reuse_waits="tile" rule was not read; likely it waits for earlier tiles on the same bytes. The kernel likely passes.

Forecast: passes.

## The check

~~~text
tile_stack_dinov_qwen_clip.py: 36 modules, 3423 lines
Relative error of output 0 in the simulator: 2.994e-03
Relative error of output 1 in the simulator: 5.937e-03
Relative error of output 2 in the simulator: 6.083e-03
1 passed
~~~

## What the pass rests on

The check passed, with relative errors 2.994e-03, 5.937e-03 and 6.083e-03, so the pass holds but its reason is unshown. From attn.py lines 59, 123 and 149 of the last grep, this look asks where chunk 1's brow bias reads stand against the "q" anchors and the xin1 read.

~~~text
$ cat -n src/qwen/attn.py | sed -n '50,128p'
50	    tables = cx.tile("tab", [P, 3, PT], F32, f"tab{ch}")
51	    inv = cx.tile("inv", [P, PT], BF16, f"inv{ch}")
52	    def finish():
53	        ps = cx.bank(f"ps_r{ch}", F32, 0, 0)
54	        for i in (1, 0):
55	            nc.tensor.matmul(ps[:, i * PT:(i + 1) * PT], r[:, 2 + i:3 + i].to_broadcast([PT, P]), cx.ident32[:], start=True, stop=True)
56	        nc.scalar.copy(inv[:], ps[:, PT:2 * PT])
57	        nc.scalar.copy(tables[:, 2], ps[:, :PT])
58	        nc.vector.tensor_tensor(out=tables[:, :2], in0=cx.rope[:, ch], in1=ps[:, :PT].unsqueeze(1).to_broadcast([P, 2, PT]), op=ALU.mult)
59	    order = ["k", "v"] + [f"q{h}" for h in range(HQ)]
60	    bias = {name: (cx.brow[:, i * E:(i + 1) * E], inv[:]) for i, name in enumerate(order)}
61	    cx.h1[ch] = SimpleNamespace(at=lambda k: h1[:, k, :], rstd=tables[:, 2], tables=tables, bias=bias, finish=finish)
62	def residual(cx, ch):
63	    nc = cx.nc
64	    ps = cx.bank(f"ps_res{ch}", BF16, 0, 0)
65	    for k in range(KT):
66	        nc.tensor.transpose(ps[:, k * OT:(k + 1) * OT], cx.xin[ch][:OT, k * P:(k + 1) * P], cx.ident[:OT, :OT])
67	    nc.scalar.copy(cx.x[ch][:].rearrange("p k t -> p (k t)"), ps[:, :KT * OT])
68	    yield 400, 0
69	def rstd_of(cx, x, name, by_table):
70	    nc = cx.nc
71	    sq = cx.tile("osend", [P, KT, OT], BF16, name + "_sq")
72	    nc.scalar.activation(out=sq[:], in_=x[:], func=ACTF.Square)
73	    yield 0, 800
74	    ps = cx.bank(name + "_ps", F32, 0 if by_table else 1, 0)
75	    if by_table:
76	        for k in range(KT):
77	            nc.tensor.matmul(ps[:, :OT], cx.ones[:], sq[:, k, :], start=k == 0, stop=k == KT - 1)
78	        r = rstd_by_table(cx, name, ps[:, :OT], OT)
79	        yield 400, 700
80	        return r
81	    for k in range(KT):
82	        nc.tensor.matmul(ps[:OT, 0:1], sq[:, k, :], cx.ones[:, 0:1], start=k == 0, stop=k == KT - 1)
83	    yield 400, 300
84	    return (yield from rstd_by_pow(cx, name, ps[:OT, 0:1]))
85	def scaled(cx, out, x, r, gain, ks):
86	    nc = cx.nc
87	    n = ks.stop - ks.start
88	    t = cx.tile("nrm", [P, KT, OT], F32)
89	    nc.vector.tensor_tensor(out=t[:, ks], in0=x[:, ks], in1=r.unsqueeze(1).to_broadcast([P, n, OT]), op=ALU.mult)
90	    nc.vector.tensor_tensor(out=out, in0=t[:, ks], in1=gain[:, ks].unsqueeze(2).to_broadcast([P, n, OT]), op=ALU.mult)
91	def later_norm(cx, l, ch):
92	    h1 = cx.h1in[ch]
93	    r = yield from rstd_of(cx, cx.x[ch], f"n1_{l}_{ch}", by_table=False)
94	    scaled(cx, h1[:, 0], cx.x[ch], r, g_a(cx, l), slice(0, KT))
95	    cx.exchange.swap((h1[:, 1], h1[:, 0]))
96	    yield 0, WAIT_H1
97	    whole = lambda i: (cx.rows[:], cx.ident[:, i:i + 1].to_broadcast([P, PT]))
98	    cx.h1[ch] = SimpleNamespace(at=lambda k: h1[:, :, k, :], rstd=None, finish=None, tables=cx.rope[:, ch],
99	                                bias={**{f"q{h}": whole(B_Q + l * HQ + h) for h in range(HQ)}, "k": whole(B_K + l), "v": whole(B_V + l)})
100	def rope_into(cx, out, src, tables, heads):
101	    nc = cx.nc
102	    half = E // 2
103	    shape = [half, heads, PT]
104	    cos, sin = tables[:, 0].unsqueeze(1), tables[:, 1].unsqueeze(1)
105	    a, b = (cx.tile(f"{n}{heads}", [P, heads, PT], F32, n) for n in ("ropea", "ropeb"))
106	    nc.vector.tensor_tensor(out=b[:half], in0=src[half:], in1=sin[half:].to_broadcast(shape), op=ALU.mult)
107	    nc.vector.tensor_tensor(out=b[half:], in0=src[:half], in1=sin[:half].to_broadcast(shape), op=ALU.mult)
108	    nc.vector.tensor_tensor(out=a[:], in0=src, in1=cos.to_broadcast([P, heads, PT]), op=ALU.mult)
109	    nc.vector.tensor_tensor(out=out, in0=a[:], in1=b[:], op=ALU.add)
110	def keys_values(cx, l, ch):
111	    nc, w, h1 = cx.nc, cx.w[l], cx.h1[ch]
112	    ps = [cx.bank(f"ps_{what}{l}_{ch}", F32, l, ch)[:, :PT] for what in "kv"]
113	    own = slice(ch * CT, ch * CT + PT)
114	    if h1.finish:
115	        yield Need("wkv", ch)
116	    for i in range(2):
117	        for k in range(KT):
118	            nc.tensor.matmul(ps[i], w.kv[i][:, k, :], h1.at(k), start=k == 0, stop=False)
119	        if h1.finish and i == 0:
120	            yield 500, 0
121	            yield Need("rope")
122	            h1.finish()
123	    for i, what in enumerate("kv"):
124	        nc.tensor.matmul(ps[i], *h1.bias[what], start=False, stop=True)
125	    rope_into(cx, cx.kT[:, own].unsqueeze(1), ps[0].unsqueeze(1), h1.tables, 1)
126	    if h1.rstd is None:
127	        nc.scalar.copy(cx.vT[:, own], ps[1])
128	    else:
~~~

The diff's queries hunk begins at line 131, and the last grep shows its bias matmul at line 149 and a post at line 151. This look, from those lines, asks which anchor queries passes between its two parts, and whether a brow read follows that anchor.

~~~text
$ cat -n src/qwen/attn.py | sed -n '128,156p'
128	    else:
129	        nc.vector.tensor_tensor(out=cx.vT[:, own], in0=ps[1], in1=h1.rstd, op=ALU.mult)
130	    kv_exchange(cx, ch)
131	    yield 1100, 0
132	    cx.drv.post("kv", l, ch, wait=WAIT_KV if l else 5000)
133	def queries(cx, l, ch):
134	    nc, w, h1 = cx.nc, cx.w[l], cx.h1[ch]
135	    qT = cx.tile("qT", [P, HQ, PT], BF16, f"qT{l}_{ch}")
136	    cx.qT[ch] = qT[:].rearrange("p h t -> p (h t)")
137	    for part in range(2):
138	        ps = cx.bank(f"ps_q{l}_{ch}_{part}", F32, l, ch)
139	        for half in range(2):
140	            if l == ch == 0:
141	                yield Need("wq", 2 * part + half)
142	            for k in range(half * 6, half * 6 + 6):
143	                for i in range(3):
144	                    mm = nc.tensor.matmul(ps[:, i * PT:(i + 1) * PT], w.q[part, half][:, k % 6, i * E:(i + 1) * E], h1.at(k),
145	                                          start=k == i == 0, stop=False, skip_group_check=True)
146	                    if k % 6 == i == 0:
147	                        passed(cx, ("q", l, ch, 2 * part + half), mm)
148	            yield 740, 0
149	        for i in range(3):
150	            nc.tensor.matmul(ps[:, i * PT:(i + 1) * PT], *h1.bias[f"q{part * 3 + i}"], start=False, stop=True, skip_group_check=True)
151	        rope_into(cx, qT[:, part * 3:part * 3 + 3], ps[:, :3 * PT].rearrange("p (h t) -> p h t", t=PT), h1.tables, 3)
152	        cx.drv.post("qT", l, ch, part, wait=120 + 1800)
153	        yield 120, 0
154	class Softmax:
155	    def __init__(self, cx, l, ch):
156	        self.cx, self.l, self.ch, self.n = cx, l, ch, ch + 1
~~~

Landing and h2all hunks of the diff stop at line 270 of attn.py, and the grep shows a Need and posts at lines 273-283. This look, from those lines, asks in which order chain traces first_norm, the queries and the residual read for chunk 1, relative to the gathering of h2.

~~~text
$ cat -n src/qwen/attn.py | sed -n '261,285p'
261	def landing(cx, l, ch, pair):
262	    n = cx.split[ch] = 3 if l == ch == 0 else 1
263	    cx.orecv[ch] = cx.tile("orecv", [P, KT, OT], BF16, f"orecv{l}_{ch}")
264	    cx.h2in[ch] = cx.tile("h2all", [P, n, N_CORES, KT // n, OT], BF16, f"h2all{l}_{ch}")
265	    outs = [*kv_slots(cx, ch), cx.orecv[ch][:], *(cx.h2in[ch][:, i] for i in range(n))]
266	    if pair:
267	        cx.h1in[ch] = cx.tile("h1", [P, 2, KT, OT], BF16, f"h1_{l}_{ch}")
268	        outs.append(cx.h1in[ch][:, 1])
269	    return outs, 2 + n + pair
270	def chain(cx, l, ch):
271	    yield from (later_norm if l else first_norm)(cx, *((l, ch) if l else (ch,)))
272	    yield from keys_values(cx, l, ch)
273	    if l == 0 and ch:
274	        yield Need("sent", 0, 0)
275	    if l == 0:
276	        yield from residual(cx, ch)
277	    if l == ch == 0:
278	        masks(cx)
279	    cx.drv.spawn(queries(cx, l, ch), rank=0 if l == ch == 0 else 1)
280	    yield from attention(cx, l, ch)
281	    yield from project(cx, l, ch)
282	    yield from ffn_input(cx, l, ch, by_table=l == 0 and ch == 0)
283	    cx.drv.post("sent", l, ch)
284	    cx.drv.post("h2", l, ch, wait=H2_WAIT if l == ch == 0 else 6000)
~~~

Lines 279 and 149 show chunk 1's queries traced after keys_values and residual, and its six query biases read brow after anchor ("q",0,1,0) at line 147. From arena.py line 60, this look asks what the docs say of a tile whose bytes another tile took before its last reader was traced.

~~~text
$ grep -rnE '[Rr]eleas.*(tile|slot)|(tile|slot).*releas|deadlocked waiting|last (use|read|access)|reuse_waits|offset=' docs
(library or docs, not printed)
~~~

The search pointed to docs/trainium-docs/programming-models/02-tile.md, lines 48-87: by line 48, tiles with offsets may share bytes, and Tile holds back the first write of one until the tiles written before on those bytes are used for the last time. This look reads there to ask what becomes of an old tile's read that is traced after the new tile's first write.

~~~text
$ cat -n docs/trainium-docs/programming-models/02-tile.md | sed -n '46,90p'
(library or docs, not printed)
~~~

The new place raises a question of contents: brow now starts at wide byte 51840, inside dinov's w7 (43776 to 56064), while load_params at setup.py fills partition 0. Without the zero fill of the other partitions, what does the check report at the bias matmuls?

The memset of brow in zero_fills guards the bias matmuls at attn.py lines 124 and 150. In layer 0 they take brow slices of all 128 partitions, but load_params fills only partition 0 by DMA. Brow now lies on bytes that dinov's w7 held: wide 51840 is 9600 + 18432 + 3 * 6912 + 3072, and w7 spans 43776 to 56064. Without the memset, partitions 1 to 127 keep older bytes, and the matmuls should read what brow never had written: a bad read.

~~~diff
--- a/src/qwen/setup.py
+++ b/src/qwen/setup.py
@@ -70,7 +70,6 @@
     return cx.prm[:, (LAYERS + l) * KT:(LAYERS + l + 1) * KT]
 def zero_fills(cx):
     nc = cx.nc
-    nc.vector.memset(cx.brow[:], 0.0)
     nc.vector.memset(cx.rows[64:, :], 0.0)
     nc.vector.memset(cx.mask[:, 0, :], 0.0)
     nc.vector.memset(cx.v[:], 0.0)
~~~

A bad read in the simulator: the first bias matmul of keys_values, attn.py line 124, reads brow on bytes last written through another tensor, likely dinov's w7, with the text \"potentially conflicting with\" or \"uninitialized\".

~~~text
tile_stack_dinov_qwen_clip.py: 36 modules, 3422 lines
E   concourse.bass_interp.WorkerFailure: Worker process crashed during simulation: 1 (exit code 1), 3 (exit code 1), 4 (exit code 1), 6 (exit code 1), 7 (exit code 1), 8 (exit code 1)
E   Worker 1 raised RuntimeError: Attempt to read data for sbuf tensor qwen_brow_9851 (id: 175) accessed memory that's potentially conflicting with
E     - dinov_w7_3764 (debug: Some(OpDebugInfo(OpDebugInfoData { op_name: None, tensorizer_id: None, filename: Some("tile_stack_dinov_qwen_clip.py"), lineno: Some(74), bass_funcname: Some("common_arena__Tiles._tile"), kernel_name: Some("test_tile_stack_dinov_qwen_clip:timed_kernel"), 
E    [len(self.mem_ids) = 766]
E   caused by RuntimeError: in instruction I-38239: OpDebugInfo(OpDebugInfoData { op_name: None, tensorizer_id: None, filename: Some("tile_stack_dinov_qwen_clip.py"), lineno: Some(1913), bass_funcname: Some("qwen_attn__keys_values"), kernel_name: Some("test_tile_stack_dinov_qwen_clip:timed_kernel"), 
E   (The other workers' errors are in this exception's `raised`, and on stderr.)
1 failed
~~~

## Why

The changed kernel passed, and one thing it depends on is the zero fill of brow. In src/qwen/setup.py, zero_fills clears the whole tile, as identity did before the change, and load_params then writes partition 0 of it by gpsimd DMAs. The first layer's bias matmuls in src/qwen/attn.py take brow slices over every partition. By the two plans, brow now lies on bytes that dinov's w7 held. With the memset removed, worker 1 stopped in keys_values on a read of qwen_brow potentially conflicting with dinov_w7. That run isolates the memset; it does not isolate the placement of brow under wd3, the shared Exchange or the other slots. In these versions, brow's bias reads held where a full memset came before the one-partition DMAs, and failed where that memset was gone.

Read before the verdict: src/common/arena.py:1-80, src/qwen/setup.py:36-115, lib/concourse/tile_rust.pyi:775-854, src/qwen/prefetch.py:1-80, src/dinov/plan.py:1-60, src/qwen/kernel.py:10-72, src/common/exchange.py:1-75, src/main.py:1-53.
